# Will this change to a Trainium2 kernel pass its check?

The kernel runs 3 model parts in a row (glmedge, zamba, falcon3) on the 8 cores of one Trainium2 chip. It is written with Tile and Bass and kept as a source tree under src/, which a build step joins into one file. The check builds it, runs it in the instruction-level simulator with the race detector on, and compares the outputs with a reference. The source before the change passes.

## The change

~~~diff
--- a/src/common/consts.py
+++ b/src/common/consts.py
@@ -1,18 +1,17 @@
 from src.common.types import BF16, F32, OP
 PLAN = [
-    ("ident", "const", 0, [128, 128], BF16), ("identf", "const", 256, [128, 128], F32), ("tri", "const", 768, [128, 128], F32),
-    ("onesf", "const", 1280, [128, 128], F32), ("ones", "const", 1792, [128, 128], BF16), ("mask", "const", 2048, [128, 128], BF16),
+    ("ident", "const", 0, [128, 128], BF16), ("identf", "const", 256, [128, 128], F32), ("tri", "const", 768, [128, 128], BF16),
+    ("ones", "const", 1792, [128, 128], BF16), ("mask", "const", 2048, [128, 128], BF16),
     ("maskT", "const", 2304, [128, 128], BF16), ("perm", "const", 2560, [128, 128], BF16), ("pick", "const", 2816, [128, 8, 128], BF16),
     ("eps6", "const", 6112, [128, 1], F32), ("eps5", "const", 6144, [128, 1], F32),
 ]
-IDENT, PERM, TRI, MASKS, PICK, QM = 10, 12, 3, 5, 9, 10
+IDENT, PERM, TRI, MASKS, PICK, QM = 9, 11, 3, 5, 9, 10
 def emit(k):
     dve, pool, s, t = k.dve, k.pool, k.s, k.t
     done = lambda i: i.then_inc(s.const_dve, 1)
     made = lambda i: i.then_inc(s.const_pool, 1)
     made(pool.memset(t.identf[:], 0.0))
     done(dve.memset(t.ones[:], 1.0))
-    done(dve.memset(t.onesf[:], 1.0))
     done(dve.memset(t.mask[:], 0.0))
     done(dve.memset(t.maskT[:], 0.0))
     done(dve.memset(t.cosd[:], 1.0))
@@ -28,8 +27,8 @@
     to, of = (a[:, 0:64].rearrange("p (i two) -> p i two", two=2) for a in (t.perm, t.ident))
     done(dve.tensor_scalar(out=to[:, :, 0], in0=of[:, :, 1], scalar1=-1.0, scalar2=None, op0=OP.mult))
     done(dve.tensor_copy(to[:, :, 1], of[:, :, 0]))
-    pool.wait_ge(s.const_dve, 4)
-    made(pool.affine_select(out=t.tri[:], in_=t.onesf[:], compare_op=OP.is_ge, fill=0.0, base=0, pattern=[[1, 128]], channel_multiplier=-1))
+    pool.wait_ge(s.const_dve, 3)
+    made(pool.affine_select(out=t.tri[:], in_=t.ones[:], compare_op=OP.is_ge, fill=0.0, base=0, pattern=[[1, 128]], channel_multiplier=-1))
     made(pool.affine_select(out=t.mask[:], in_=t.mask[:], compare_op=OP.is_ge, fill=-1e30, base=0, pattern=[[-1, 128]], channel_multiplier=1))
     made(pool.affine_select(out=t.maskT[:], in_=t.maskT[:], compare_op=OP.is_ge, fill=-1e30, base=0, pattern=[[1, 128]], channel_multiplier=-1))
     made(pool.memset(t.pick[:], 0.0))
--- a/src/common/sems.py
+++ b/src/common/sems.py
@@ -8,9 +8,9 @@
     oproj_pe oproj_dve oproj_act ss_pe ss_dve
     ffn_pe ffn_dve ffn_act down_pe down_dve down_act add_pe x2_dve x2_act
     zc_dve zc_act zp_pe zu_dve dt_pe dt_dve dt_act run_pe run_dve run_tp run_act
-    cv_pe cv_act cv_dve lk_pe lk_act vd_pe vd_dve z_pe zs_dve z_dve z_act
+    cv_pe cv_act cv_dve lk_pe lk_act vd_pe vd_dve z_pe zs_dve z_dve z_act z_pool
     fd_pe fd_act fd_dve mx_pe gt_dve gt_act zo_pe zo_dve zo_act x3_dve
-    kt_pe kt_dve kt_act fx_dve fx_act fx_pool fx_pe x3_here fin_here
+    kt_pe kt_dve kt_act fx_dve fx_act fx_pe x3_here fin_here
     out_pe out_act y_sent yo_done sent told entered
     end_pe end_act end_dve end_pool
 """
--- a/src/falcon3/attend.py
+++ b/src/falcon3/attend.py
@@ -5,7 +5,7 @@
     t, s = k.t, k.s
     k.pe.wait_ge(s.const_pool, consts.QM)
     k.pe.wait_ge(s.kt_dve, 8)
-    k.pe.wait_ge(s.fx_dve, 10)
+    k.pe.wait_ge(s.fx_dve, 9)
     for i in range(4):
         for c in range(2):
             for n in range(4):
@@ -15,29 +15,29 @@
     t, s, ps = k.t, k.s, k.bank[1][:, 0:257]
     stat = [t.fstat[:, i:i + 1] for i in range(4)]
     k.dve.wait_ge(s.fx_pe, 3)
-    softmax.shift(k, ps, stat, config.SCALE, s.fx_dve, 10)
-    k.act.wait_ge(s.fx_dve, 12)
+    softmax.shift(k, ps, stat, config.SCALE, s.fx_dve, 9)
+    k.act.wait_ge(s.fx_dve, 11)
     softmax.exponent(k, t.fp[:, 0:257], ps, stat[1], stat[2], config.SCALE).then_inc(s.fx_act, 1)
-    k.dve.wait_ge(s.fx_act, 5)
-    softmax.divide(k, [(t.fp[:, 0:257], stat[3])], stat, s.fx_dve, 12)
+    k.dve.wait_ge(s.fx_act, 6)
+    softmax.divide(k, [(t.fp[:, 0:257], stat[3])], stat, s.fx_dve, 11)
 def turn(k):
     t, s = k.t, k.s
     half, row = k.bank[1].bitcast(BF16), k.bank[1][:, 128:256]
-    k.pe.wait_ge(s.fx_dve, 14)
+    k.pe.wait_ge(s.fx_dve, 13)
     for h in range(2):
         k.pe.transpose(half[:, h * 128:(h + 1) * 128], t.fp[:, h * 128:(h + 1) * 128], t.ident[:])
     k.pe.matmul(row, t.fp[:, 256:257].to_broadcast([128, 128]), t.ident[:], start=True, stop=True).then_inc(s.fx_pe, 1)
     k.dve.wait_ge(s.fx_pe, 4)
     k.dve.tensor_copy(t.fpT[:].rearrange("p h n j -> p (h n j)"), half[:, 0:256]).then_inc(s.fx_dve, 1)
     k.dve.tensor_copy(t.fpb[:].rearrange("p n j -> p (n j)"), row).then_inc(s.fx_dve, 1)
-    k.dve.wait_ge(s.fx_dve, 16)
+    k.dve.wait_ge(s.fx_dve, 15)
     wide = [128, 4, 4, 2]
     for c in range(2):
         k.dve.tensor_tensor(out=t.fnew[:, c], in0=t.fa[:, 6 + c, :].rearrange("p (n i) -> p n i", n=4).unsqueeze(3).to_broadcast(wide),
                             in1=t.fpb[:, :, 0:8].rearrange("p n (i g) -> p n i g", g=2), op=OP.mult).then_inc(s.fx_dve, 1)
 def mix(k):
     t, s, ps = k.t, k.s, k.bank[1]
-    k.pe.wait_ge(s.fx_dve, 16)
+    k.pe.wait_ge(s.fx_dve, 15)
     for i in range(2):
         k.pe.wait_ge(s.full[plan.V[i]], plan.FULL_V[i])
     for c in range(2):
@@ -47,7 +47,7 @@
                 last = k.pe.matmul(ps[:, 32 * c + 2 * b:32 * c + 2 * b + 2], cache[:, h, c * 128:(c + 1) * 128], t.fpT[:, h, b // 4, i:i + 2], start=h == 0, stop=h == 1)
     last.then_inc(s.fx_pe, 1)
     k.dve.wait_ge(s.fx_pe, 5)
-    k.dve.wait_ge(s.fx_dve, 18)
+    k.dve.wait_ge(s.fx_dve, 17)
     flat = lambda a: a.rearrange("p c n i g -> p (c n i g)")
     k.dve.tensor_tensor(out=t.fmT[:].rearrange("p c b g -> p (c b g)"), in0=flat(t.fnew[:]), in1=ps[:, 0:64], op=OP.add).then_inc(s.fx_dve, 1)
 
--- a/src/falcon3/final.py
+++ b/src/falcon3/final.py
@@ -6,11 +6,10 @@
     k.dve.wait_ge(s.fin_here, 16)
     for i in range(2):
         k.dve.tensor_tensor(out=t.fsum[:, i, :], in0=two(t.fin[:, 4 * i:4 * i + 2, :]), in1=two(t.fin[:, 4 * i + 2:4 * i + 4, :]), op=OP.add).then_inc(s.fx_dve, 1)
-    k.dve.wait_ge(s.fx_dve, 22)
+    k.dve.wait_ge(s.fx_dve, 21)
     a, b = (t.fsum[:, i, :].rearrange("p (h n i) -> p n h i", h=2, n=16) for i in range(2))
     k.dve.tensor_tensor(out=t.fy[:], in0=a, in1=b, op=OP.add).then_inc(s.fx_dve, 1)
-    k.pe.wait_ge(s.fx_dve, 23)
-    k.pe.wait_ge(s.z_dve, 3)
+    k.pe.wait_ge(s.fx_dve, 22)
     k.pe.wait_ge(s.fd_act, 12)
     for j, bank in enumerate(BANKS):
         ps = k.bank[bank].bitcast(BF16)
--- a/src/falcon3/keys.py
+++ b/src/falcon3/keys.py
@@ -5,7 +5,7 @@
     t, s, i = k.t, k.s, b // 8
     half = k.bank[b % 2].bitcast(BF16)
     if b == 0:
-        k.pe.wait_ge(s.vd_dve, 2)
+        k.pe.wait_ge(s.vd_dve, 3)
     if b % 8 == 0:
         k.pe.wait_ge(s.full[plan.K[i]], plan.FULL_K[i])
     if b > 1:
--- a/src/falcon3/oproj.py
+++ b/src/falcon3/oproj.py
@@ -3,7 +3,7 @@
 from src.falcon3 import config, plan
 def project(k):
     t, s, ps = k.t, k.s, k.bank[1]
-    k.pe.wait_ge(s.fx_dve, 19)
+    k.pe.wait_ge(s.fx_dve, 18)
     for i in range(2):
         k.pe.wait_ge(s.full[plan.O[i]], plan.FULL_O[i])
     for n in range(16):
@@ -12,7 +12,7 @@
     last.then_inc(s.fx_pe, 1)
     k.dve.wait_ge(s.fx_pe, 6)
     four = lambda a: a.rearrange("p (r m i) -> p r m i", r=8, m=2)
-    k.dve.scalar_tensor_tensor(out=four(t.part[:]), in0=t.xr[:, :, 64:96].rearrange("p r (m i) -> p r m i", m=2), scalar=config.SHARE, in1=four(ps[:, 0:256]), op0=OP.mult, op1=OP.add).then_inc(s.fx_dve, 1)
-    k.pool.wait_ge(s.fx_dve, 20)
+    k.dve.scalar_tensor_tensor(out=four(t.part[:]), in0=t.xr[:, :, 32:64].rearrange("p r (m i) -> p r m i", m=2), scalar=config.SHARE, in1=four(ps[:, 0:256]), op0=OP.mult, op1=OP.add).then_inc(s.fx_dve, 1)
+    k.pool.wait_ge(s.fx_dve, 19)
     exchange.to_all(k, t.fin[:], t.part[:], s.fin_here, s.sent)
 
--- a/src/falcon3/plan.py
+++ b/src/falcon3/plan.py
@@ -2,9 +2,9 @@
 S5, S4 = 5 * 8192, 4 * 8192
 PLAN = [
     ("kT", "keys", 0, [128, 16, 2, 258], BF16), ("qm", "keys", 16512, [128, 2, 4, 136], BF16), ("yo", "keys", 0, [32, 2048], BF16),
-    ("m_x3", "message", 16000, [128, 8, 96], BF16), ("xr", "message", 14464, [128, 8, 96], BF16),
+    ("m_x3", "message", 16000, [128, 8, 64], BF16), ("xr", "message", 14464, [128, 8, 64], BF16),
     ("fin", "weights", S4, [128, 8, 256], BF16),
-    ("sx", "weights", S5, [128, 2, 2, 16], BF16), ("rx", "weights", S5 + 3776, [128, 2, 2, 16], BF16), ("fsq", "weights", S5 + 128, [128, 2, 32], BF16), ("fss", "weights", S5 + 256, [128, 16], F32),
+    ("fsq", "weights", S5 + 3776, [128, 8, 2, 16], BF16),
     ("frs", "weights", S5 + 320, [128, 16], F32), ("fa", "weights", S5 + 384, [128, 8, 16], F32), ("ft", "weights", S5 + 896, [128, 2, 3, 16], F32),
     ("fp", "weights", S5 + 1280, [128, 258], BF16), ("fpT", "weights", S5 + 1824, [128, 2, 4, 32], BF16), ("fpb", "weights", S5 + 2336, [128, 4, 32], F32),
     ("fnew", "weights", S5 + 2848, [128, 2, 4, 4, 2], F32), ("fmT", "weights", S5 + 3104, [128, 2, 16, 2], BF16), ("fstat", "weights", S5 + 3232, [128, 4], F32),
--- a/src/falcon3/qkv.py
+++ b/src/falcon3/qkv.py
@@ -1,13 +1,17 @@
 from src.common import matmul, norm, stream, vectors
-from src.common.types import AF, AX, F32, OP
+from src.common.types import AF, OP
 from src.falcon3 import config, plan
-def statistics(k):
-    t, s = k.t, k.s
-    k.dve.wait_ge(s.x3_here, 16)
-    k.dve.tensor_reduce(out=t.fss[:], in_=t.xr[:, :, 32:64].bitcast(F32).rearrange("p r i -> p i r"), axis=AX.X, op=OP.add).then_inc(s.fx_dve, 1)
-    k.act.wait_ge(s.fx_dve, 3)
-    k.act.activation(t.frs[:], t.fss[:], AF.Ln, bias=norm.eps_tile(k, config.EPS)[:], scale=1.0 / config.FEATURES).then_inc(s.fx_act, 1)
-    k.act.wait_ge(s.fx_act, 3)
+def squares(k):
+    k.act.wait_ge(k.s.x3_here, 16)
+    k.act.activation(k.t.fsq[:].rearrange("p r m i -> p r (m i)"), k.t.xr[:, :, 32:64], AF.Square).then_inc(k.s.fx_act, 1)
+def _statistics(k):
+    t, s, ps = k.t, k.s, k.bank[5][:, 448:464]
+    k.pe.wait_ge(s.out_act, 4)
+    k.pe.wait_ge(s.fx_act, 3)
+    matmul.run(k, ps, [(t.ones[:], t.fsq[:, r, m, :]) for r in range(8) for m in range(2)]).then_inc(s.fx_pe, 1)
+    k.act.wait_ge(s.fx_pe, 1)
+    k.act.activation(t.frs[:], ps, AF.Ln, bias=norm.eps_tile(k, config.EPS)[:], scale=1.0 / config.FEATURES).then_inc(s.fx_act, 1)
+    k.act.wait_ge(s.fx_act, 4)
     k.act.activation(t.frs[:], t.frs[:], AF.Exp, scale=-0.5).then_inc(s.fx_act, 1)
 def _weights(k, name, c0, c):
     if name == "q":
@@ -25,19 +29,21 @@
     for i, (name, c0) in enumerate(config.BLOCKS):
         pairs = [(_weights(k, name, c0, c), t.xr[:, c // 2, c % 2 * 16:c % 2 * 16 + 16]) for c in range(16)]
         last = matmul.run(k, k.bank[1][:, 16 * i:16 * i + 16], pairs)
+        if i == 2:
+            _statistics(k)
     last.then_inc(s.fx_pe, 1)
 def rotate(k):
     t, s = k.t, k.s
     cos, sin = (t.vec[:, c:c + 1] for c in (vectors.COS, vectors.SIN))
     step = lambda i: i.then_inc(s.fx_dve, 1)
     k.dve.wait_ge(s.fx_pe, 2)
-    k.dve.wait_ge(s.fx_act, 4)
+    k.dve.wait_ge(s.fx_act, 5)
     step(k.dve.tensor_tensor(out=t.fa[:], in0=k.bank[1][:, 0:128].rearrange("p (n i) -> p n i", n=8), in1=t.frs[:].unsqueeze(1).to_broadcast([128, 8, 16]), op=OP.mult))
-    k.dve.wait_ge(s.fx_dve, 4)
+    k.dve.wait_ge(s.fx_dve, 3)
     lo, hi = t.fa[:, 0:3, :], t.fa[:, 3:6, :]
     step(k.dve.tensor_scalar(out=t.ft[:, 0], in0=hi, scalar1=sin, scalar2=None, op0=OP.mult))
     step(k.dve.tensor_scalar(out=t.ft[:, 1], in0=lo, scalar1=sin, scalar2=None, op0=OP.mult))
-    k.dve.wait_ge(s.fx_dve, 6)
+    k.dve.wait_ge(s.fx_dve, 5)
     k.dve.wait_ge(s.kt_act, 8)
     for c, (x, op) in enumerate(((lo, OP.subtract), (hi, OP.add))):
         q = t.qm[:, c].rearrange("p n (b s) -> p s (n b)", s=34)[:, 0:2, :]
--- a/src/falcon3/tokens.py
+++ b/src/falcon3/tokens.py
@@ -1,35 +1,17 @@
 from src.common import exchange, vectors
-from src.common.types import AF, F32, OP
+from src.common.types import OP
 def emit(k):
-    t, s, ps = k.t, k.s, k.bank[5][:, 448:480]
+    t, s = k.t, k.s
     tok = t.x3[:, :, 0:64].rearrange("p m (i two) -> p m i two", two=2)[:, :, :, 1]
-    halves = lambda a: a.rearrange("p m (h i) -> p m h i", h=2)
-    by_half = lambda a: a.rearrange("p h m i -> p m h i")
-    gain = t.vec[:, vectors.FA:vectors.FA + 2].unsqueeze(2).to_broadcast([128, 2, 32])
-    k.dve.wait_ge(s.z_pe, 3)
+    out, shape = t.m_x3[:].rearrange("p (d h) (w m i) -> p d h w m i", d=4, w=2, m=2), [128, 4, 2, 16]
+    half = lambda h: tok[:, :, 16 * h:16 * h + 16].unsqueeze(1).to_broadcast(shape)
+    gain = t.vec[:, vectors.FA:vectors.FA + 2].unsqueeze(1).unsqueeze(3).to_broadcast(shape)
     k.dve.wait_ge(s.x3_dve, 2)
-    k.dve.tensor_tensor(out=by_half(t.sx[:]), in0=halves(tok), in1=halves(gain), op=OP.mult).then_inc(s.fx_dve, 1)
-    k.act.wait_ge(s.z_pe, 3)
     k.act.wait_ge(s.x3_dve, 2)
-    k.act.activation(t.fsq[:], tok, AF.Square).then_inc(s.fx_act, 1)
-    k.pe.wait_ge(s.fx_act, 1)
-    k.pe.wait_ge(s.x3_dve, 2)
-    for m in range(2):
-        last = k.pe.matmul(ps, t.ones[:], t.fsq[:, m, :], start=m == 0, stop=m == 1)
-    last.then_inc(s.fx_pe, 1)
-    k.pool.wait_ge(s.x3_dve, 2)
-    k.pool.tensor_copy(by_half(t.rx[:]), halves(tok)).then_inc(s.fx_pool, 1)
-    out = t.m_x3[:].rearrange("p (d h) c -> p d h c", d=4)
-    four = lambda a, n: a.unsqueeze(1).to_broadcast([128, 4, 2, n])
-    flat = lambda a: a.rearrange("p h m i -> p h (m i)")
-    k.dve.wait_ge(s.fx_dve, 1)
-    k.dve.tensor_copy(out[:, :, :, 0:32], four(flat(t.sx[:]), 32)).then_inc(s.fx_dve, 1)
-    k.act.wait_ge(s.fx_pe, 1)
-    k.act.copy(out[:, :, :, 32:64].bitcast(F32), four(ps.rearrange("p (h i) -> p h i", h=2), 16)).then_inc(s.fx_act, 1)
-    k.pool.wait_ge(s.fx_pool, 1)
-    k.pool.tensor_copy(out[:, :, :, 64:96], four(flat(t.rx[:]), 32)).then_inc(s.fx_pool, 1)
+    for h in range(2):
+        k.dve.tensor_tensor(out=out[:, :, h, 0], in0=half(h), in1=gain, op=OP.mult).then_inc(s.fx_dve, 1)
+        k.act.copy(out[:, :, h, 1], half(h)).then_inc(s.fx_act, 1)
     k.pool.wait_ge(s.fx_dve, 2)
     k.pool.wait_ge(s.fx_act, 2)
-    k.pool.wait_ge(s.fx_pool, 2)
     exchange.to_each(k, t.xr[:], t.m_x3[:], s.x3_here, s.sent)
 
--- a/src/schedule.py
+++ b/src/schedule.py
@@ -68,73 +68,74 @@
     project.spread(k, 2)
     project.scale(k, 2)
     project.gate_scale(k, 1)
+    for part in range(2):
+        project.gate(k, 2, part)
     down.store(k, 2)
     dt.run(k)
+    project.gate_scale(k, 2)
     for i in range(4):
         conv.convolve(k, i)
+        if i:
+            project.gate_tanh(k, i - 1)
     dt.turn(k)
     for i in range(4, 6):
         conv.convolve(k, i)
+    k.act.preload_act_table_set(norm.TABLE)
     link.products(k)
 def zamba_back(k):
     turn = lambda *which: [keys.turn(k, i) for i in which]
+    project.gate_silu(k, 0)
     for g in range(2):
         scan.fade(k, 0, g, 0)
-    for r in range(3):
-        link.values(k, r)
-    project.gate_silu(k, 0)
-    for part in range(2):
-        project.gate(k, 2, part)
-    scan.mix(k, 0, 0)
-    scan.mix(k, 0, 1)
-    project.gate_scale(k, 2)
+    link.values(k, 0)
+    scan.fade(k, 1, 0, 0)
+    for g in range(2):
+        scan.mix(k, 0, g)
     gate.emit(k, 0)
-    for r in range(2):
-        scan.fade(k, 1, 0, r)
-        turn(r)
+    link.values(k, 1)
+    scan.fade(k, 1, 0, 1)
     zoproj.project(k, 0, FRONT)
     gate.sums(k, 0)
     zoproj.project(k, 0, REAR)
+    project.gate_silu(k, 1)
+    link.values(k, 2)
+    for r in range(2):
+        scan.fade(k, 1, 1, r)
+    for g in range(2):
+        scan.mix(k, 1, g)
+    gate.emit(k, 1)
+    turn(0, 1, 2, 3)
     for b in range(3):
         outputs.arrived(k, 0, b)
-    for r in range(2):
-        scan.fade(k, 1, 1, r)
-        turn(2 + r)
-    project.gate_silu(k, 1)
-    project.gate_silu(k, 2)
-    k.act.preload_act_table_set(norm.TABLE)
-    scan.mix(k, 1, 0)
-    scan.mix(k, 1, 1)
-    gate.emit(k, 1)
-    turn(4, 5, 6, 7, 8, 9, 10, 11)
+    zoproj.project(k, 1, FRONT)
+    gate.sums(k, 1)
     zoproj.add(k, 0)
     tokens.emit(k)
-    zoproj.project(k, 1, FRONT)
+    zoproj.project(k, 1, REAR)
+    project.gate_silu(k, 2)
     for r in range(3):
         scan.fade(k, 2, 0, r)
-        turn(12 + r)
-    turn(15)
-    gate.sums(k, 1)
-    zoproj.project(k, 1, REAR)
-    fqkv.statistics(k)
+        turn(4 + 2 * r, 5 + 2 * r)
+    zoproj.store(k, 0)
+    turn(10, 11, 12, 13, 14, 15)
+    fqkv.squares(k)
     fqkv.project(k)
-    fqkv.rotate(k)
-    zoproj.store(k, 0)
     scan.mix(k, 2, 0)
     scan.fade(k, 2, 1, 0)
+    fqkv.rotate(k)
+    scan.fade(k, 2, 1, 1)
     attend.scores(k)
     attend.weigh(k)
-    for r in (1, 2):
-        scan.fade(k, 2, 1, r)
+    scan.fade(k, 2, 1, 2)
+    attend.turn(k)
     scan.mix(k, 2, 1)
+    attend.mix(k)
     gate.emit(k, 2)
-    attend.turn(k)
-    attend.mix(k)
     zoproj.project(k, 2, FRONT)
     gate.sums(k, 2)
-    outputs.arrived(k, 1, 0)
     zoproj.project(k, 2, REAR)
     foproj.project(k)
+    outputs.arrived(k, 1, 0)
     zoproj.add(k, 1)
     zoproj.store(k, 1)
     zoproj.add(k, 2)
--- a/src/zamba/conv.py
+++ b/src/zamba/conv.py
@@ -4,8 +4,8 @@
     t, s = k.t, k.s
     k.pe.wait_ge(s.zu_dve, 6)
     k.pe.wait_ge(s.ss_dve, 6)
-    if i == 1:
-        k.pe.wait_ge(s.zs_dve, 2)
+    if i < 2:
+        k.pe.wait_ge(s.zs_dve, 2 + i)
     if i < 2:
         q = slice(64 * i, 64 * i + 64)
         ps = k.bank[6 + i][0:64, 0:384]
--- a/src/zamba/dt.py
+++ b/src/zamba/dt.py
@@ -26,16 +26,21 @@
     k.dve.wait_ge(s.dt_dve, 4)
     k.dve.wait_ge(s.zc_act, 1)
     k.dve.scalar_tensor_tensor(out=t.da[:], in0=t.dt[:], scalar=-1.0, in1=t.ea[:].unsqueeze(1).to_broadcast([128, 3, 8]), op0=OP.mult, op1=OP.mult).then_inc(s.dt_dve, 1)
+    for i, (out, one, other) in enumerate(((t.dp[:, :, 0], t.da, None), (t.dr[:], t.da, t.dp[:, :, 0]), (t.dp[:, :, 1], t.dr, None), (t.dp[:, :, 2], t.dr, t.dp[:, :, 1]))):
+        k.dve.wait_ge(s.dt_dve, 5 + i)
+        ins = k.dve.tensor_copy(out, one[:]) if other is None else k.dve.tensor_tensor(out=out, in0=one[:], in1=other, op=OP.subtract)
+        ins.then_inc(s.dt_dve, 1)
     k.dve.tensor_scalar(out=t.dh[:], in0=t.dt[:], scalar1=config.HALF, scalar2=None, op0=OP.mult).then_inc(s.dt_dve, 1)
 def run(k):
     t, s, ps = k.t, k.s, k.bank[4]
-    k.pe.wait_ge(s.dt_dve, 5)
+    k.pe.wait_ge(s.dt_dve, 9)
     for b in range(3):
-        for r in range(b + 1):
-            last = k.pe.matmul(ps[:, 32 + 8 * b:40 + 8 * b], t.tri[:] if r == b else t.onesf[:], t.da[:, r, :], start=r == 0, stop=r == b)
+        pairs = [(t.tri[:] if r == b else t.ones[:], t.dp[:, r, i]) for r in range(b + 1) for i in range(3)]
+        last = matmul.run(k, ps[:, 32 + 8 * b:40 + 8 * b], pairs)
     last.then_inc(s.run_pe, 1)
     sums, parts = ps[:, 32:56].rearrange("p (b h) -> p b h", b=3), t.split[:, 0]
     k.dve.wait_ge(s.run_pe, 1)
+    k.dve.wait_ge(s.dt_dve, 10)
     k.dve.tensor_copy(parts[:, :, 0:8], sums).then_inc(s.run_dve, 1)
     k.dve.wait_ge(s.run_dve, 1)
     k.dve.tensor_tensor(out=t.dr[:], in0=sums, in1=parts[:, :, 0:8], op=OP.subtract).then_inc(s.run_dve, 1)
--- a/src/zamba/gate.py
+++ b/src/zamba/gate.py
@@ -2,27 +2,17 @@
 from src.common.types import AF, F32, OP
 from src.zamba import config
 def emit(k, b):
-    t, s, cols = k.t, k.s, slice(b * 128, (b + 1) * 128)
-    four = lambda a: a.rearrange("p (j t) -> p j t", j=4)
-    wide = lambda a: a.unsqueeze(2).to_broadcast([128, 4, 128])
-    k.dve.wait_ge(s.zc_dve, 26)
-    k.dve.wait_ge(s.cv_pe, 6)
-    k.dve.wait_ge(s.gt_dve, 4 * b)
-    k.dve.tensor_tensor(out=four(t.skipv[:]), in0=t.uT[:, :, cols], in1=wide(t.skip[:]), op=OP.mult).then_inc(s.gt_dve, 1)
+    t, s = k.t, k.s
     k.dve.wait_ge(s.mx_pe, 2 * b + 2)
-    k.dve.wait_ge(s.gt_dve, 4 * b + 1)
-    k.dve.tensor_tensor(out=t.ga[:], in0=k.bank[4][:], in1=t.skipv[:], op=OP.add).then_inc(s.gt_dve, 1)
-    k.dve.wait_ge(s.gt_dve, 4 * b + 2)
-    k.dve.wait_ge(s.z_dve, b + 1)
-    k.dve.wait_ge(s.gt_act, b)
-    k.dve.tensor_tensor(out=t.gg[:], in0=t.ga[:], in1=t.sz[:, b % 2, :], op=OP.mult).then_inc(s.gt_dve, 1)
-    k.dve.wait_ge(s.gt_dve, 4 * b + 3)
+    k.dve.wait_ge(s.z_pool, b + 1)
     if b == 0:
         k.dve.wait_ge(s.sent, 16 * 9)
     elif b == 2:
         k.dve.wait_ge(s.zo_pe, 4)
-    k.dve.tensor_tensor(out=t.mg[:, b % 2], in0=four(t.gg[:]), in1=wide(t.go[:]), op=OP.mult).then_inc(s.gt_dve, 1)
-    k.act.wait_ge(s.gt_dve, 4 * b + 3)
+    k.dve.tensor_tensor(out=t.mg[:, b % 2].rearrange("p j t -> p (j t)"), in0=k.bank[4][:], in1=t.zg[:, b, :], op=OP.mult).then_inc(s.gt_dve, 1)
+    k.dve.wait_ge(s.gt_act, b)
+    k.dve.tensor_tensor(out=t.gg[:], in0=k.bank[4][:], in1=t.zs[:, b, :], op=OP.mult).then_inc(s.gt_dve, 1)
+    k.act.wait_ge(s.gt_dve, 2 * b + 2)
     k.act.wait_ge(s.ss_pe, 6 + b)
     k.act.activation(t.gq[:].rearrange("p j t -> p (j t)"), t.gg[:], AF.Square, scale=config.HALF).then_inc(s.gt_act, 1)
 def sums(k, b):
@@ -31,11 +21,10 @@
     if b == 0:
         k.pe.wait_ge(s.bc_act, 9)
         k.pe.wait_ge(s.out_act, 3)
+    elif b == 1:
+        k.pe.wait_ge(s.ss_dve, 7)
     else:
-        k.pe.wait_ge(s.bc_act, 10)
-        k.pe.wait_ge(s.x3_dve, 1)
-        k.pe.wait_ge(s.fx_act, 2)
-        k.pe.wait_ge(s.out_act, 2 + b)
+        k.pe.wait_ge(s.fx_act, 4)
     norm.partial(k, k.t.gq[:], ps)
     k.dve.wait_ge(s.ss_pe, 7 + b)
     k.dve.wait_ge(s.part_sent[(3 + b) % 2], 16 * ((3 + b) // 2))
--- a/src/zamba/link.py
+++ b/src/zamba/link.py
@@ -10,14 +10,15 @@
         k.act.wait_ge(s.lk_pe, (1, 3, 3)[r])
         k.act.activation(t.link[:, r, r * 128:], places[r], AF.Copy, scale=config.HALF * config.HALF).then_inc(s.lk_act, 1)
 def values(k, r):
-    t, s, half = k.t, k.s, k.bank[(0, 1, 4)[r]].bitcast(BF16)
+    t, s, half = k.t, k.s, k.bank[r % 2].bitcast(BF16)
+    k.pe.wait_ge(s.vd_dve, r // 2)
     k.pe.wait_ge(s.cv_dve, 6)
     k.pe.wait_ge(s.run_act, 2)
     for b in range(4):
         last = k.pe.transpose(half[:, b * 128:(b + 1) * 128], t.uT[:, b, r * 128:(r + 1) * 128], t.ident[:])
     last.then_inc(s.vd_pe, 1)
     k.dve.wait_ge(s.vd_pe, r + 1)
-    k.dve.wait_ge(s.dt_dve, 6)
+    k.dve.wait_ge(s.dt_dve, 10)
     k.dve.tensor_tensor(out=t.vd[:, r, :].rearrange("p (h e) -> p h e", e=64), in0=half[:, 0:512].rearrange("p (h e) -> p h e", e=64),
                         in1=t.dh[:, r, :].unsqueeze(2).to_broadcast([128, 8, 64]), op=OP.mult).then_inc(s.vd_dve, 1)
 
--- a/src/zamba/oproj.py
+++ b/src/zamba/oproj.py
@@ -7,8 +7,7 @@
         for i in range(2):
             k.pe.wait_ge(s.full[plan.O[i]], plan.FULL_O[i])
         k.pe.wait_ge(s.lk_act, 3)
-    k.pe.wait_ge(s.gt_dve, 4 * b + 4)
-    k.pe.wait_ge(s.zs_dve, 3)
+    k.pe.wait_ge(s.gt_dve, 2 * b + 1)
     weights = lambda j: stream.view(k, plan.O[j // 2], 2, 2048)[:, j % 2, :]
     partial.groups(k, 3 + b, b, span, (6, 7), weights, [t.mg[:, b % 2, j, :] for j in range(4)], (s.zo_pe, s.zo_act, s.zo_dve))
     if span[-1] < 3:
@@ -24,8 +23,7 @@
     k.act.wait_ge(s.recv[exchange.ZPART][b], 16)
     norm.gathered(k, 9 + b, exchange.sums(k, exchange.ZPART, b), config.INNER, config.EPS)
     k.pe.wait_ge(s.recv[exchange.ZPART][b], 16)
-    k.pe.wait_ge(s.ss_dve, (7, 9, 9)[b])
-    k.pe.wait_ge(s.out_act, 3 + b)
+    k.pe.wait_ge(*((s.ss_dve, 8), (s.ss_dve, 9), (s.out_act, 5))[b])
     partial.add(k, exchange.ZPART, b, ps[:, 0:256])
     norm.spread(k, 9 + b, 5, 27 + 3 * b, first=256)
     k.dve.wait_ge(s.bc_act, 10 + b)
@@ -35,7 +33,6 @@
     k.dve.tensor_tensor(out=t.x3[:, :, cols], in0=t.zy[:], in1=t.x2[:, :, cols], op=OP.add).then_inc(s.x3_dve, 1)
 def store(k, b):
     k.pe.wait_ge(k.s.x3_dve, 2 * b + 2)
-    k.pe.wait_ge(k.s.ss_dve, (8, 9, 9)[b])
     outputs.turn(k, 1, b, k.t.x3, k.bank[5][:])
     outputs.send(k, 1, b)
 
--- a/src/zamba/plan.py
+++ b/src/zamba/plan.py
@@ -1,8 +1,7 @@
 from src.common.types import BF16, F32
 PLAN = [
-    ("diag", "scratch", 0, [128, 5, 4, 128], BF16), ("sz", "scratch", 2048, [128, 2, 512], BF16),
-    ("zs", "gather", 20576, [128, 2, 512], BF16),
-    ("skipv", "scratch", 4096, [128, 512], BF16),
+    ("diag", "scratch", 0, [128, 5, 4, 128], BF16), ("zs", "gather", 20576, [128, 3, 512], BF16),
+    ("dp", "scratch", 21248, [128, 3, 3, 8], BF16), ("dskip", "scratch", 22016, [128, 4, 128], BF16), ("zg", "scratch", 24064, [128, 3, 512], BF16),
     ("u", "scratch", 5120, [128, 5, 388], BF16), ("pz", "scratch", 5120, [128, 4, 512], BF16),
     ("uT", "scratch", 9216, [128, 4, 384], BF16), ("pg", "scratch", 12288, [64, 2, 384], BF16), ("link", "scratch", 13824, [128, 3, 384], BF16),
     ("vd", "scratch", 16128, [128, 3, 512], BF16), ("ez", "scratch", 19200, [128, 2, 512], BF16),
@@ -10,7 +9,7 @@
     ("zy", "state", 3072, [128, 2, 128], F32), ("nrun", "state", 4096, [128, 384], BF16), ("th", "state", 4864, [128, 512], BF16),
     ("dx", "state", 5888, [128, 3, 8], F32), ("dl", "state", 5984, [128, 3, 8], F32), ("dt", "state", 6080, [128, 3, 8], F32),
     ("dh", "state", 6176, [128, 3, 8], F32), ("da", "state", 6272, [128, 3, 8], F32), ("dr", "state", 6368, [128, 3, 8], F32),
-    ("split", "state", 6464, [128, 2, 3, 24], BF16), ("ea", "state", 6752, [128, 8], F32), ("skip", "state", 6784, [128, 4], BF16),
+    ("split", "state", 6464, [128, 2, 3, 24], BF16), ("ea", "state", 6752, [128, 8], F32), ("skip", "state", 6784, [128, 4], F32),
     ("go", "state", 6816, [128, 4], BF16), ("run", "state", 6848, [128, 384], BF16),
     ("mg", "message", 0, [128, 2, 4, 128], BF16),
     ("x3", "message", 12928, [128, 2, 384], BF16),
--- a/src/zamba/prep.py
+++ b/src/zamba/prep.py
@@ -22,6 +22,9 @@
         rows = slice(64 * i, 64 * i + 64)
         made(k.dve.tensor_scalar(out=t.skip[rows, :], in0=heads[rows, :, i], scalar1=config.HALF, scalar2=None, op0=OP.mult))
     made(k.dve.tensor_scalar(out=t.go[:], in0=t.vec[:, vectors.GO:vectors.GO + 4], scalar1=config.HALF, scalar2=None, op0=OP.mult))
+    k.dve.wait_ge(s.zc_dve, 25)
+    for j in range(4):
+        made(k.dve.tensor_scalar(out=t.dskip[:, j, :], in0=t.ident[:], scalar1=t.skip[:, j:j + 1], scalar2=None, op0=OP.mult))
     k.act.wait_ge(s.x2_dve, 7)
     k.act.activation(t.ea[:], t.heads[:, 1, :], AF.Exp).then_inc(s.zc_act, 1)
 
--- a/src/zamba/project.py
+++ b/src/zamba/project.py
@@ -1,6 +1,7 @@
 from src.common import exchange, matmul, norm, stream
 from src.common.types import AF, OP
 from src.zamba import config, plan
+GATE = (7, 6, 7)
 def _weights(k, slots, c, cols):
     return stream.view(k, slots[c // 8], 8, 512)[:, c % 8, cols]
 def _x(k, c, b):
@@ -44,32 +45,28 @@
         if b == 0:
             for i in range(2):
                 k.pe.wait_ge(s.full[plan.Z[i]], plan.FULL_Z[i])
-        k.pe.wait_ge(s.x2_dve, 4)
-        k.pe.wait_ge(s.ss_dve, 5)
-        k.pe.wait_ge(s.zs_dve, b)
-        if b == 2:
-            k.pe.wait_ge(s.lk_act, 3)
+        k.pe.wait_ge(s.x2_dve, (4, 7, 4)[b])
+        k.pe.wait_ge(s.ss_dve, (5, 6, 5)[b])
+        k.pe.wait_ge(s.zs_dve, b // 2)
     for j in (2 * part, 2 * part + 1):
-        last = matmul.run(k, k.bank[7][:, j * 128:(j + 1) * 128], [(_weights(k, plan.Z, c, slice(j * 128, j * 128 + 128)), _x(k, c, b)) for c in range(16)])
+        last = matmul.run(k, k.bank[GATE[b]][:, j * 128:(j + 1) * 128], [(_weights(k, plan.Z, c, slice(j * 128, j * 128 + 128)), _x(k, c, b)) for c in range(16)])
     if part:
         last.then_inc(s.z_pe, 1)
+def _four(a):
+    return a.rearrange("p (j t) -> p j t", j=4)
 def gate_scale(k, b):
     t, s = k.t, k.s
     k.dve.wait_ge(s.z_pe, b + 1)
     k.dve.wait_ge(s.x2_dve, 9)
-    if b == 2:
-        k.dve.wait_ge(s.z_dve, 1)
-    k.dve.tensor_tensor(out=t.zs[:, b % 2, :].rearrange("p (j t) -> p j t", j=4), in0=k.bank[7].rearrange("p (j t) -> p j t", j=4),
-                        in1=t.bc[:, b, :].unsqueeze(1).to_broadcast([128, 4, 128]), op=OP.mult).then_inc(s.zs_dve, 1)
+    k.dve.tensor_tensor(out=_four(t.zs[:, b, :]), in0=_four(k.bank[GATE[b]]), in1=t.bc[:, b, :].unsqueeze(1).to_broadcast([128, 4, 128]), op=OP.mult).then_inc(s.zs_dve, 1)
+def gate_tanh(k, b):
+    k.act.wait_ge(k.s.zs_dve, b + 1)
+    k.act.activation(k.t.zg[:, b, :], k.t.zs[:, b, :], AF.Tanh, scale=config.HALF).then_inc(k.s.z_act, 1)
 def gate_silu(k, b):
     t, s = k.t, k.s
-    k.act.wait_ge(s.zs_dve, b + 1)
-    k.act.wait_ge(s.cv_dve, 6)
-    k.act.wait_ge(s.z_dve, b)
-    k.act.activation(t.th[:], t.zs[:, b % 2, :], AF.Tanh, scale=config.HALF).then_inc(s.z_act, 1)
     k.dve.wait_ge(s.z_act, b + 1)
-    k.dve.wait_ge(s.cv_pe, 6)
-    if b == 2:
-        k.dve.wait_ge(s.gt_dve, 3)
-    k.dve.scalar_tensor_tensor(out=t.sz[:, b % 2, :], in0=t.th[:], scalar=1.0, in1=t.zs[:, b % 2, :], op0=OP.add, op1=OP.mult).then_inc(s.z_dve, 1)
+    k.dve.scalar_tensor_tensor(out=t.zs[:, b, :], in0=t.zg[:, b, :], scalar=1.0, in1=t.zs[:, b, :], op0=OP.add, op1=OP.mult).then_inc(s.z_dve, 1)
+    k.pool.wait_ge(s.z_dve, b + 1)
+    k.pool.wait_ge(s.zc_dve, 26)
+    k.pool.tensor_tensor(out=_four(t.zg[:, b, :]), in0=_four(t.zs[:, b, :]), in1=t.go[:].unsqueeze(2).to_broadcast([128, 4, 128]), op=OP.mult).then_inc(s.z_pool, 1)
 
--- a/src/zamba/scan.py
+++ b/src/zamba/scan.py
@@ -36,14 +36,17 @@
 def mix(k, b, g):
     t, s = k.t, k.s
     if g == 0:
-        k.pe.wait_ge(s.vd_dve, 3)
-        if b > 0:
-            k.pe.wait_ge(s.gt_dve, 4 * b - 2)
+        k.pe.wait_ge(s.zc_dve, 30)
+        k.pe.wait_ge(s.cv_dve, 6)
+        k.pe.wait_ge(s.vd_dve, b + 1)
+        k.pe.wait_ge(s.gt_dve, 2 * b)
+        for j in range(4):
+            k.pe.matmul(k.bank[4][:, j * 128:(j + 1) * 128], t.dskip[:, j, :], t.uT[:, j, b * 128:(b + 1) * 128], start=j == 0, stop=False)
     k.pe.wait_ge(s.fd_dve, tile(b, g, b) + 1)
     for i in range(4):
         h = 4 * g + i
         out = k.bank[4][64 * (h % 2):64 * (h % 2) + 64, h // 2 * 128:h // 2 * 128 + 128]
         for r in range(b + 1):
-            last = k.pe.matmul(out, t.vd[:, r, h * 64:(h + 1) * 64], t.pz[:, tile(b, g, r) % 4, i * 128:(i + 1) * 128], start=r == 0, stop=r == b)
+            last = k.pe.matmul(out, t.vd[:, r, h * 64:(h + 1) * 64], t.pz[:, tile(b, g, r) % 4, i * 128:(i + 1) * 128], start=False, stop=h >= 6 and r == b)
     last.then_inc(s.mx_pe, 1)
 
~~~

## Review

The diff moves link.values from banks (0, 1, 4) to banks r % 2 and interleaves it with scan.fade and scan.mix. This look at src/zamba/link.py asks which banks link.products fills, which engine reads them, and whether values waits for those reads before it writes bank 0 or bank 1.

~~~text
$ cat -n src/zamba/link.py | sed -n '1,30p'
1	from src.common.types import AF, BF16, OP
2	from src.zamba import config
3	def products(k):
4	    t, s = k.t, k.s
5	    k.pe.wait_ge(s.cv_dve, 2)
6	    places = [k.bank[6][:, 0:384], k.bank[7][:, 0:256], k.bank[7][:, 256:384]]
7	    for r in range(3):
8	        k.pe.matmul(places[r], t.pg[:, 0, r * 128:(r + 1) * 128], t.pg[:, 1, r * 128:], start=True, stop=True).then_inc(s.lk_pe, 1)
9	    for r in range(3):
10	        k.act.wait_ge(s.lk_pe, (1, 3, 3)[r])
11	        k.act.activation(t.link[:, r, r * 128:], places[r], AF.Copy, scale=config.HALF * config.HALF).then_inc(s.lk_act, 1)
12	def values(k, r):
13	    t, s, half = k.t, k.s, k.bank[(0, 1, 4)[r]].bitcast(BF16)
14	    k.pe.wait_ge(s.cv_dve, 6)
15	    k.pe.wait_ge(s.run_act, 2)
16	    for b in range(4):
17	        last = k.pe.transpose(half[:, b * 128:(b + 1) * 128], t.uT[:, b, r * 128:(r + 1) * 128], t.ident[:])
18	    last.then_inc(s.vd_pe, 1)
19	    k.dve.wait_ge(s.vd_pe, r + 1)
20	    k.dve.wait_ge(s.dt_dve, 6)
21	    k.dve.tensor_tensor(out=t.vd[:, r, :].rearrange("p (h e) -> p h e", e=64), in0=half[:, 0:512].rearrange("p (h e) -> p h e", e=64),
22	                        in1=t.dh[:, r, :].unsqueeze(2).to_broadcast([128, 8, 64]), op=OP.mult).then_inc(s.vd_dve, 1)
~~~

Lines 6 to 11 show link.products filling banks 6 and 7 with ACT reading them; values writes its bank after cv_dve 6 and run_act 2, which says nothing yet of scan.fade. The diff now interleaves scan.fade and scan.mix with values. Which banks and pz tiles does scan.fade use, and what do its waits order?

~~~text
$ cat -n src/zamba/scan.py | sed -n '1,50p'
1	from src.common import consts
2	from src.common.types import AF, OP
3	def tile(b, g, r):
4	    return (b + 1) * (b + g) + r
5	def group_of(q):
6	    b = 0 if q < 2 else 1 if q < 6 else 2
7	    return 2 * b + (q - b * (b + 1)) // (b + 1)
8	def fade(k, b, g, r):
9	    t, s, q = k.t, k.s, tile(b, g, r)
10	    ps, cols, row = k.bank[2 + q % 2], slice(b * 128, b * 128 + 128), slice(r * 128, r * 128 + 128)
11	    if q == 0:
12	        k.pe.wait_ge(s.run_act, 2)
13	        k.pe.wait_ge(s.const_pool, consts.PICK)
14	    if q < 2:
15	        k.pe.wait_ge(s.cv_dve, 5 + q)
16	    else:
17	        k.pe.wait_ge(s.fd_act, q - 1)
18	    for i in range(4):
19	        pick, out = t.pick[:, 4 * g + i, :], ps[:, i * 128:(i + 1) * 128]
20	        k.pe.matmul(out, pick, t.run[:, cols], start=True, stop=False)
21	        last = k.pe.matmul(out, t.nrun[:, row], pick, start=False, stop=r < b)
22	        if r == b:
23	            last = k.pe.matmul(out, t.ident[:], t.maskT[:], start=False, stop=True)
24	    last.then_inc(s.fd_pe, 1)
25	    k.act.wait_ge(s.fd_pe, q + 1)
26	    k.act.wait_ge(s.fd_dve, max(q - 1, 0))
27	    k.act.activation(t.ez[:, q % 2, :], ps[:], AF.Exp).then_inc(s.fd_act, 1)
28	    k.dve.wait_ge(s.fd_act, q + 1)
29	    k.dve.wait_ge(s.lk_act, 3)
30	    if q < 4:
31	        k.dve.wait_ge(s.cv_pe, 6)
32	    else:
33	        k.dve.wait_ge(s.mx_pe, group_of(q - 4) + 1)
34	    k.dve.tensor_tensor(out=t.pz[:, q % 4, :].rearrange("p (i t) -> p i t", i=4), in0=t.ez[:, q % 2, :].rearrange("p (i t) -> p i t", i=4),
35	                        in1=t.link[:, r, cols].unsqueeze(1).to_broadcast([128, 4, 128]), op=OP.mult).then_inc(s.fd_dve, 1)
36	def mix(k, b, g):
37	    t, s = k.t, k.s
38	    if g == 0:
39	        k.pe.wait_ge(s.vd_dve, 3)
40	        if b > 0:
41	            k.pe.wait_ge(s.gt_dve, 4 * b - 2)
42	    k.pe.wait_ge(s.fd_dve, tile(b, g, b) + 1)
43	    for i in range(4):
44	        h = 4 * g + i
45	        out = k.bank[4][64 * (h % 2):64 * (h % 2) + 64, h // 2 * 128:h // 2 * 128 + 128]
46	        for r in range(b + 1):
47	            last = k.pe.matmul(out, t.vd[:, r, h * 64:(h + 1) * 64], t.pz[:, tile(b, g, r) % 4, i * 128:(i + 1) * 128], start=r == 0, stop=r == b)
48	    last.then_inc(s.mx_pe, 1)
~~~

Scan lines 10, 27 and 45 show fade in banks 2 and 3 with ACT reads counted by fd_act, and mix in bank 4, so values in banks 0 and 1 meets neither. The diff enlarges zs in gather and adds dp, dskip and zg in scratch, and enlarges and moves fsq in weights. Which tiles and region sizes lie at those byte offsets?

~~~text
$ grep -rnE '"(scratch|gather)"|"weights", S5|scratch *[=:]|gather *[=:]|"fsum"|"fy"|REGION' src
src/common/arena.py:15:REGIONS = {
src/common/arena.py:16:    "const": (CONST, STATE), "state": (STATE, MESSAGE), "message": (MESSAGE, GATHER), "gather": (GATHER, WEIGHTS),
src/common/arena.py:17:    "weights": (WEIGHTS, KEYS), "keys": (KEYS, SCRATCH), "scratch": (SCRATCH, END),
src/common/arena.py:23:            low, high = REGIONS[region]
src/common/stream.py:6:    ("late", "gather", exchange.SPARE, [128, SLOT_BYTES // 2], BF16),
src/common/vectors.py:6:    ("wdtn", "scratch", 22016, [16, 1024], BF16), ("cosn", "const", 5664, [128, 3, 32], BF16), ("sinn", "const", 5856, [128, 3, 32], BF16), ("xown", "state", 12288, [128, 3, 256], BF16),
src/common/exchange.py:10:    ("g_mix", "gather", 0, [128, 3, 8, 256], BF16), ("g_x2", "gather", 0, [128, 3, 8, 258], BF16),
src/common/exchange.py:11:    ("g_x1", "gather", 12384, [128, 3, 8, 258], BF16), ("g_part", "gather", 24768, [128, 3, 8, 258], BF16),
src/zamba/plan.py:3:    ("diag", "scratch", 0, [128, 5, 4, 128], BF16), ("sz", "scratch", 2048, [128, 2, 512], BF16),
src/zamba/plan.py:4:    ("zs", "gather", 20576, [128, 2, 512], BF16),
src/zamba/plan.py:5:    ("skipv", "scratch", 4096, [128, 512], BF16),
src/zamba/plan.py:6:    ("u", "scratch", 5120, [128, 5, 388], BF16), ("pz", "scratch", 5120, [128, 4, 512], BF16),
src/zamba/plan.py:7:    ("uT", "scratch", 9216, [128, 4, 384], BF16), ("pg", "scratch", 12288, [64, 2, 384], BF16), ("link", "scratch", 13824, [128, 3, 384], BF16),
src/zamba/plan.py:8:    ("vd", "scratch", 16128, [128, 3, 512], BF16), ("ez", "scratch", 19200, [128, 2, 512], BF16),
src/glmedge/plan.py:3:    ("x", "gather", 12384, [128, 3, 2048], BF16), ("xg", "gather", 24768, [128, 16, 384], BF16),
src/glmedge/plan.py:8:    ("tables", "scratch", 0, [128, 2, 384], F32), ("raw", "scratch", 3072, [128, 2, 3, 128], BF16),
src/glmedge/plan.py:9:    ("ra", "scratch", 5632, [128, 3, 128], F32), ("rb", "scratch", 7168, [128, 3, 128], F32), ("rot", "scratch", 8704, [128, 3, 384], BF16),
src/glmedge/plan.py:10:    ("v", "scratch", 11008, [128, 3, 128], BF16),
src/glmedge/plan.py:11:    ("gs", "scratch", 0, [128, 2, 768], F32), ("silu", "scratch", 12800, [128, 3, 768], F32),
src/glmedge/plan.py:12:    ("sq", "scratch", 11776, [128, 2, 2, 128], BF16),
src/falcon3/plan.py:7:    ("sx", "weights", S5, [128, 2, 2, 16], BF16), ("rx", "weights", S5 + 3776, [128, 2, 2, 16], BF16), ("fsq", "weights", S5 + 128, [128, 2, 32], BF16), ("fss", "weights", S5 + 256, [128, 16], F32),
src/falcon3/plan.py:8:    ("frs", "weights", S5 + 320, [128, 16], F32), ("fa", "weights", S5 + 384, [128, 8, 16], F32), ("ft", "weights", S5 + 896, [128, 2, 3, 16], F32),
src/falcon3/plan.py:9:    ("fp", "weights", S5 + 1280, [128, 258], BF16), ("fpT", "weights", S5 + 1824, [128, 2, 4, 32], BF16), ("fpb", "weights", S5 + 2336, [128, 4, 32], F32),
src/falcon3/plan.py:10:    ("fnew", "weights", S5 + 2848, [128, 2, 4, 4, 2], F32), ("fmT", "weights", S5 + 3104, [128, 2, 16, 2], BF16), ("fstat", "weights", S5 + 3232, [128, 4], F32),
src/falcon3/plan.py:11:    ("part", "weights", S5 + 3264, [128, 256], BF16), ("fsum", "keys", 4096, [128, 2, 512], F32), ("fy", "keys", 8192, [128, 16, 2, 16], BF16),
~~~

Printed offsets give g_x1 in gather from 12384 and wdtn in scratch at 22016, where dskip starts; zs at 20576 lies inside g_x1; the region sizes were not shown. This look at src/common/exchange.py asks what g_x1 and g_part hold late in the run, which slots ZPART uses, and where SPARE starts.

~~~text
$ cat -n src/common/exchange.py | sed -n '1,75p'
1	from src.common.types import BF16, F32, GROUPS, I32
2	MIX, X1, PART, X2, ZPART = range(5)
3	KIND = ("mix", "x1", "part", "x2", "zpart")
4	TO_EACH = (False, False, True, False, True)
5	WIDTH = (256, 258, 258, 258, 258)
6	BYTES = 3 * 3 * 8 * 258 * 2
7	SPARE = 12384
8	CREDITS = 2
9	PLAN = [
10	    ("g_mix", "gather", 0, [128, 3, 8, 256], BF16), ("g_x2", "gather", 0, [128, 3, 8, 258], BF16),
11	    ("g_x1", "gather", 12384, [128, 3, 8, 258], BF16), ("g_part", "gather", 24768, [128, 3, 8, 258], BF16),
12	    ("m_mix", "message", 0, [128, 3, 256], BF16), ("m_x1", "message", 1536, [128, 3, 258], BF16),
13	    ("m_x2", "message", 3104, [128, 3, 258], BF16), ("m_part", "message", 4672, [128, 2, 8, 258], BF16),
14	]
15	def place(k, kind, b):
16	    return (k.t.g_mix, k.t.g_x1, k.t.g_part, k.t.g_x2, k.t.g_part)[kind][:, b]
17	def sums(k, kind, b):
18	    return place(k, kind, b)[:, :, 256:258].bitcast(F32).rearrange("p r o -> p (r o)")
19	def enter(k):
20	    k.pool.remote_sem_update_broadcast(k.s.entered, k.s.told, bir_kernel_barrier=GROUPS)
21	def to_all(k, out, message, here, sent):
22	    k.pool.remote_dma_broadcast_einops(out.bitcast(I32), message.bitcast(I32), remote_sem=here, local_sem=sent, repeat="R p c -> S p R c")
23	def to_columns(k, out, message, here, sent):
24	    k.pool.remote_dma_broadcast_einops(out.bitcast(I32), message.bitcast(I32), remote_sem=here, local_sem=sent, repeat="R p c -> S p (R c)")
25	def to_each(k, out, message, here, sent):
26	    k.pool.remote_dma_broadcast_einops(out.bitcast(I32), message.bitcast(I32), remote_sem=here, local_sem=sent, rearrange="R p S c -> S p R c")
27	def send(k, kind, b, message, sent):
28	    out, here = place(k, kind, b)[:, :, 0:message.shape[-1]], k.s.recv[kind][b]
29	    if TO_EACH[kind]:
30	        to_each(k, out, message, here, sent)
31	    else:
32	        to_all(k, out, message, here, sent)
33	def tell(k, c, kind):
34	    k.pool.remote_sem_update_broadcast(k.s.credit[c], k.s.told, release=[place(k, kind, b) for b in range(3)])
~~~

Exchange lines 7 and 11 put SPARE at 12384 and g_x1 there; ZPART goes to g_part at 24768, beyond the new end of zs, 20576 + 3072 = 23648. dskip shares 22016 with wdtn and onesf is removed. Who reads wdtn, who uses onesf, tri, and the const_dve counts, and where does scratch end?

~~~text
$ grep -rnE 'wdtn|onesf|t\.tri|IDENT|PERM\b|const_dve, [0-9]|fx_pool|SCRATCH|END =|x1_pe|t\.(th|sz|skipv)\b|import .*matmul|\.fx_dve, [0-9]+\)$' src
src/common/clock.py:2:    k.pe.wait_ge(k.s.const_dve, 1)
src/common/partial.py:1:from src.common import exchange, matmul
src/common/arena.py:7:FIRST, END = 16512, 229344
src/common/arena.py:14:SCRATCH = KEYS + 18720
src/common/arena.py:17:    "weights": (WEIGHTS, KEYS), "keys": (KEYS, SCRATCH), "scratch": (SCRATCH, END),
src/common/consts.py:4:    ("onesf", "const", 1280, [128, 128], F32), ("ones", "const", 1792, [128, 128], BF16), ("mask", "const", 2048, [128, 128], BF16),
src/common/consts.py:8:IDENT, PERM, TRI, MASKS, PICK, QM = 10, 12, 3, 5, 9, 10
src/common/consts.py:11:    done = lambda i: i.then_inc(s.const_dve, 1)
src/common/consts.py:15:    done(dve.memset(t.onesf[:], 1.0))
src/common/consts.py:27:    dve.wait_ge(s.const_dve, IDENT)
src/common/consts.py:31:    pool.wait_ge(s.const_dve, 4)
src/common/consts.py:32:    made(pool.affine_select(out=t.tri[:], in_=t.onesf[:], compare_op=OP.is_ge, fill=0.0, base=0, pattern=[[1, 128]], channel_multiplier=-1))
src/common/vectors.py:6:    ("wdtn", "scratch", 22016, [16, 1024], BF16), ("cosn", "const", 5664, [128, 3, 32], BF16), ("sinn", "const", 5856, [128, 3, 32], BF16), ("xown", "state", 12288, [128, 3, 256], BF16),
src/common/vectors.py:32:    put(t.wdtn[:], ins["zamba_w_dt"].rearrange("(k p) c -> k (p c)", k=16))
src/common/vectors.py:38:    of = k.t.wdtn[:].rearrange("k (p c) -> k c p", c=8)
src/common/sems.py:13:    kt_pe kt_dve kt_act fx_dve fx_act fx_pool fx_pe x3_here fin_here
src/zamba/project.py:1:from src.common import exchange, matmul, norm, stream
src/zamba/project.py:69:    k.act.activation(t.th[:], t.zs[:, b % 2, :], AF.Tanh, scale=config.HALF).then_inc(s.z_act, 1)
src/zamba/project.py:74:    k.dve.scalar_tensor_tensor(out=t.sz[:, b % 2, :], in0=t.th[:], scalar=1.0, in1=t.zs[:, b % 2, :], op0=OP.add, op1=OP.mult).then_inc(s.z_dve, 1)
src/zamba/dt.py:1:from src.common import exchange, matmul
src/zamba/dt.py:35:            last = k.pe.matmul(ps[:, 32 + 8 * b:40 + 8 * b], t.tri[:] if r == b else t.onesf[:], t.da[:, r, :], start=r == 0, stop=r == b)
src/zamba/gate.py:11:    k.dve.tensor_tensor(out=four(t.skipv[:]), in0=t.uT[:, :, cols], in1=wide(t.skip[:]), op=OP.mult).then_inc(s.gt_dve, 1)
src/zamba/gate.py:14:    k.dve.tensor_tensor(out=t.ga[:], in0=k.bank[4][:], in1=t.skipv[:], op=OP.add).then_inc(s.gt_dve, 1)
src/zamba/gate.py:18:    k.dve.tensor_tensor(out=t.gg[:], in0=t.ga[:], in1=t.sz[:, b % 2, :], op=OP.mult).then_inc(s.gt_dve, 1)
src/zamba/conv.py:19:    th = (t.th, t.ga)[i % 2][0:ps.shape[0], 0:384]
src/glmedge/ffn.py:1:from src.common import exchange, matmul, norm, stream
src/glmedge/qkv.py:1:from src.common import consts, matmul, stream
src/glmedge/qkv.py:33:    k.pe.wait_ge(s.const_dve, consts.PERM)
src/glmedge/prep.py:21:        k.pe.wait_ge(s.const_dve, consts.IDENT)
src/glmedge/prep.py:40:    k.act.wait_ge(k.s.const_dve, consts.IDENT)
src/glmedge/oproj.py:1:from src.common import exchange, matmul, norm, stream, vectors
src/falcon3/tokens.py:11:    k.dve.tensor_tensor(out=by_half(t.sx[:]), in0=halves(tok), in1=halves(gain), op=OP.mult).then_inc(s.fx_dve, 1)
src/falcon3/tokens.py:21:    k.pool.tensor_copy(by_half(t.rx[:]), halves(tok)).then_inc(s.fx_pool, 1)
src/falcon3/tokens.py:25:    k.dve.wait_ge(s.fx_dve, 1)
src/falcon3/tokens.py:26:    k.dve.tensor_copy(out[:, :, :, 0:32], four(flat(t.sx[:]), 32)).then_inc(s.fx_dve, 1)
src/falcon3/tokens.py:29:    k.pool.wait_ge(s.fx_pool, 1)
src/falcon3/tokens.py:30:    k.pool.tensor_copy(out[:, :, :, 64:96], four(flat(t.rx[:]), 32)).then_inc(s.fx_pool, 1)
src/falcon3/tokens.py:31:    k.pool.wait_ge(s.fx_dve, 2)
src/falcon3/tokens.py:33:    k.pool.wait_ge(s.fx_pool, 2)
src/falcon3/final.py:8:        k.dve.tensor_tensor(out=t.fsum[:, i, :], in0=two(t.fin[:, 4 * i:4 * i + 2, :]), in1=two(t.fin[:, 4 * i + 2:4 * i + 4, :]), op=OP.add).then_inc(s.fx_dve, 1)
(65 lines in all)
~~~

The 40 lines shown name onesf only in consts and dt.py, which imports matmul, and show vectors line 38 viewing wdtn; 25 further lines were cut, and the number for END was given as 229344. Where in src/schedule.py do the wdtn turn, prep, the gates, the down stage and the bank 6 users stand in order?

~~~text
$ cat -n src/schedule.py | sed -n '22,100p'
22	    vectors.angles(k)
23	    stream.emit(k, [q])
24	    small = vectors.load(k)
25	    for load in (o, gate):
26	        stream.emit(k, [load])
27	        next(small)
28	    vectors.taps(k)
29	    k.pid = k.sp.partition_id()
30	    for kind, b in ((exchange.MIX, 0), (exchange.MIX, 1), (exchange.X1, 0), (exchange.MIX, 2), (exchange.X1, 1)):
31	        k.sp.wait_ge(k.s.recv[kind][b], 16)
32	    for layer_loads in (loads.late, zloads.pair, zloads.early, floads.keys, zloads.last, floads.loads, floads.last):
33	        stream.emit(k, layer_loads(k))
34	    k.act.preload_act_table_set(norm.TABLE)
35	    exchange.enter(k)
36	    consts.emit(k)
37	    prep.gain(k)
38	def zamba_front(k):
39	    project.statistics(k, 0)
40	    project.project(k, 0, 0)
41	    down.hand_over(k, 1)
42	    project.project(k, 0, 1)
43	    dt.project(k, 0)
44	    project.spread(k, 0)
45	    project.scale(k, 0)
46	    project.gate(k, 0, 0)
47	    down.add(k, 2)
48	    down.tell(k)
49	    project.gate(k, 0, 1)
50	    down.hand_over(k, 2)
51	    for b in range(2):
52	        down.store(k, b)
53	    project.statistics(k, 1)
54	    for part in range(2):
55	        project.project(k, 1, part)
56	    dt.project(k, 1)
57	    project.spread(k, 1)
58	    project.scale(k, 1)
59	    zprep.factors(k)
60	    project.gate_scale(k, 0)
61	    for part in range(2):
62	        project.gate(k, 1, part)
63	    project.statistics(k, 2)
64	    for part in range(2):
65	        project.project(k, 2, part)
66	    dt.project(k, 2)
67	    dt.softplus(k)
68	    project.spread(k, 2)
69	    project.scale(k, 2)
70	    project.gate_scale(k, 1)
71	    down.store(k, 2)
72	    dt.run(k)
73	    for i in range(4):
74	        conv.convolve(k, i)
75	    dt.turn(k)
76	    for i in range(4, 6):
77	        conv.convolve(k, i)
78	    link.products(k)
79	def zamba_back(k):
80	    turn = lambda *which: [keys.turn(k, i) for i in which]
81	    for g in range(2):
82	        scan.fade(k, 0, g, 0)
83	    for r in range(3):
84	        link.values(k, r)
85	    project.gate_silu(k, 0)
86	    for part in range(2):
87	        project.gate(k, 2, part)
88	    scan.mix(k, 0, 0)
89	    scan.mix(k, 0, 1)
90	    project.gate_scale(k, 2)
91	    gate.emit(k, 0)
92	    for r in range(2):
93	        scan.fade(k, 1, 0, r)
94	        turn(r)
95	    zoproj.project(k, 0, FRONT)
96	    gate.sums(k, 0)
97	    zoproj.project(k, 0, REAR)
98	    for b in range(3):
99	        outputs.arrived(k, 0, b)
100	    for r in range(2):
~~~

Schedule lines 38 to 78 place zprep.factors before dt.project(k, 2), and the diff puts gate(k, 2) ahead of down.store(k, 2); the wdtn turn and the banks were not shown. zg now ends at scratch offset 24064 + 3072 = 27136. Does src/common/arena.py leave that much room, and does it refuse anything else?

~~~text
$ cat -n src/common/arena.py | sed -n '1,45p'
1	from types import SimpleNamespace
2	from src.common.types import BF16, F32
3	from src.common import consts, exchange, norm, outputs, stream, vectors
4	from src.falcon3 import plan as falcon3
5	from src.glmedge import plan as glmedge
6	from src.zamba import plan as zamba
7	FIRST, END = 16512, 229344
8	CONST = FIRST
9	STATE = CONST + 7168
10	MESSAGE = STATE + 14080
11	GATHER = MESSAGE + 17536
12	WEIGHTS = GATHER + exchange.BYTES
13	KEYS = WEIGHTS + stream.LATE * stream.SLOT_BYTES
14	SCRATCH = KEYS + 18720
15	REGIONS = {
16	    "const": (CONST, STATE), "state": (STATE, MESSAGE), "message": (MESSAGE, GATHER), "gather": (GATHER, WEIGHTS),
17	    "weights": (WEIGHTS, KEYS), "keys": (KEYS, SCRATCH), "scratch": (SCRATCH, END),
18	}
19	def place(nc):
20	    tensors, placed = SimpleNamespace(), []
21	    for plan in (consts.PLAN, vectors.PLAN, norm.PLAN, exchange.PLAN, stream.PLAN, outputs.PLAN, glmedge.PLAN, zamba.PLAN, falcon3.PLAN):
22	        for name, region, first, shape, dtype in plan:
23	            low, high = REGIONS[region]
24	            size = 2 if dtype == BF16 else 4
25	            for n in shape[1:]:
26	                size *= n
27	            assert low + first + size <= high, (name, low + first + size - high)
28	            tensor = nc.alloc_sbuf_tensor_at(name, shape, dtype, offset=low + first)
29	            setattr(tensors, name, tensor)
30	            placed.append(tensor)
31	    return tensors, placed
32	def banks(nc):
33	    psum = nc.alloc_psum_tensor("psum", [128, 8, 512], F32)
34	    return psum, [psum[:, i, :] for i in range(8)]
~~~

Arena lines 7 to 29 assert only region limits: wdtn to 24064 already fits, so LATE is at most 11, and with 11 slots zg at 27136 still ends below END. Open: dskip over wdtn, the new gate in bank 6, and bank 7 or 5 reuse. Which lines of src use each bank and the wdtn result?

~~~text
$ grep -rnE 'k\.bank\[|bank\[\(|BANKS =|wdt\b|of\[|vectors\.[a-z_]+\(k|outputs\.turn' src
src/schedule.py:18:    vectors.gain(k)
src/schedule.py:22:    vectors.angles(k)
src/schedule.py:24:    small = vectors.load(k)
src/schedule.py:28:    vectors.taps(k)
src/common/clock.py:6:        k.pe.matmul(k.bank[bank][:, 0:128], k.t.ones[:], k.t.ones[:], start=True, stop=True)
src/common/norm.py:20:    t, s, ps = k.t, k.s, k.bank[bank][:, first:first + 128 * count]
src/common/partial.py:7:        ps, before = k.bank[banks[i % len(banks)]], i - len(banks)
src/common/consts.py:29:    done(dve.tensor_scalar(out=to[:, :, 0], in0=of[:, :, 1], scalar1=-1.0, scalar2=None, op0=OP.mult))
src/common/consts.py:30:    done(dve.tensor_copy(to[:, :, 1], of[:, :, 0]))
src/common/vectors.py:5:    ("gain", "const", 5312, [128, 16], BF16), ("gainf", "const", 5344, [128, 16], F32), ("wdt", "const", 5408, [128, 16, 8], BF16),
src/common/vectors.py:40:        k.pe.transpose(steps[:, c * 16:(c + 1) * 16], of[:, c, :], k.t.ident[0:16, 0:16])
src/zamba/link.py:6:    places = [k.bank[6][:, 0:384], k.bank[7][:, 0:256], k.bank[7][:, 256:384]]
src/zamba/link.py:13:    t, s, half = k.t, k.s, k.bank[(0, 1, 4)[r]].bitcast(BF16)
src/zamba/project.py:21:        matmul.run(k, k.bank[b % 2][:, j * 128:(j + 1) * 128], [(_weights(k, plan.V, c, slice(j * 128, j * 128 + 128)), _x(k, c, b)) for c in range(16)])
src/zamba/project.py:24:        matmul.run(k, k.bank[2 + b % 2][:, 0:128], [(w[:, c, :], _x(k, c, b)) for c in range(16)]).then_inc(s.zp_pe, 1)
src/zamba/project.py:39:    k.dve.tensor_tensor(out=t.u[:, 0:4, cols], in0=k.bank[b % 2][:].rearrange("p (j t) -> p j t", j=4), in1=t.bc[:, b, :].unsqueeze(1).to_broadcast([128, 4, 128]), op=OP.mult).then_inc(s.zu_dve, 1)
src/zamba/project.py:40:    k.dve.tensor_tensor(out=t.u[:, 4, cols], in0=k.bank[2 + b % 2][:, 0:128], in1=t.bc[:, b, :], op=OP.mult).then_inc(s.zu_dve, 1)
src/zamba/project.py:53:        last = matmul.run(k, k.bank[7][:, j * 128:(j + 1) * 128], [(_weights(k, plan.Z, c, slice(j * 128, j * 128 + 128)), _x(k, c, b)) for c in range(16)])
src/zamba/project.py:62:    k.dve.tensor_tensor(out=t.zs[:, b % 2, :].rearrange("p (j t) -> p j t", j=4), in0=k.bank[7].rearrange("p (j t) -> p j t", j=4),
src/zamba/dt.py:10:    pairs = [(x[:, c // 2, c % 2 * 128:c % 2 * 128 + 128], k.t.wdt[:, c, :]) for c in range(16)]
src/zamba/dt.py:11:    matmul.run(k, k.bank[4][:, 8 * b:8 * b + 8], pairs).then_inc(s.dt_pe, 1)
src/zamba/dt.py:17:        k.dve.scalar_tensor_tensor(out=t.dx[:, b, :], in0=k.bank[4][:, 8 * b:8 * b + 8], scalar=t.rs[:, 6 + b:7 + b], in1=t.heads[:, 0, :], op0=OP.mult, op1=OP.add).then_inc(s.dt_dve, 1)
src/zamba/dt.py:31:    t, s, ps = k.t, k.s, k.bank[4]
src/zamba/dt.py:49:    t, s, half = k.t, k.s, k.bank[4][:].bitcast(BF16)
src/zamba/gate.py:14:    k.dve.tensor_tensor(out=t.ga[:], in0=k.bank[4][:], in1=t.skipv[:], op=OP.add).then_inc(s.gt_dve, 1)
src/zamba/gate.py:29:    s, ps = k.s, k.bank[5][:, 384 + b:385 + b]
src/zamba/conv.py:11:        ps = k.bank[6 + i][0:64, 0:384]
src/zamba/conv.py:14:        ps = k.bank[i - 2][:, 0:384]
src/zamba/loads.py:8:        out.append((slot, free[i], [(to[:, a:a + 4, :], of[:, 8 * i + a:8 * i + a + 4, :]) for a in (0, 4)]))
src/zamba/loads.py:22:        out.append((slot, (k.s.ffn_pe, 12), [(to[:, j], of[:, 2 * i + j]) for j in range(2)]))
src/zamba/scan.py:10:    ps, cols, row = k.bank[2 + q % 2], slice(b * 128, b * 128 + 128), slice(r * 128, r * 128 + 128)
src/zamba/scan.py:45:        out = k.bank[4][64 * (h % 2):64 * (h % 2) + 64, h // 2 * 128:h // 2 * 128 + 128]
src/zamba/oproj.py:23:    t, s, cols, ps = k.t, k.s, slice(b * 128, (b + 1) * 128), k.bank[5]
src/zamba/oproj.py:39:    outputs.turn(k, 1, b, k.t.x3, k.bank[5][:])
src/glmedge/down.py:22:    t, s, cols, ps = k.t, k.s, slice(b * 128, (b + 1) * 128), k.bank[6 + b % 2]
src/glmedge/down.py:37:    s, ps = k.s, k.bank[6 + b % 2]
src/glmedge/down.py:50:    outputs.turn(k, 0, b, k.t.x2, k.bank[5][:])
src/glmedge/order.py:21:    vectors.own(k)
src/glmedge/attention.py:11:        ps, u = k.bank[6 + h], 2 * b + h
src/glmedge/attention.py:22:        softmax.exponent(k, t.p[:, u, :n], k.bank[6 + u % 2][:, :n], t.stat[:, 1, u:u + 1], t.stat[:, 2, u:u + 1], config.SCALE).then_inc(s.att_act, 1)
(75 lines in all)
~~~

The lines show wdt read by dt.project, with no wait printed, and down.add and down.hand_over in bank 6 + b % 2, so b = 2 meets the new gate(1) there. The changed scan.mix starts bank 4 with start only for j == 0. Do docs say whether a start flag covers the whole bank or the written columns?

~~~text
$ grep -rnE 'start *=|start flag|[Zz]ero.region|pending|stop *=|accumulation group|accumulat(e|ing|ion).*(bank|PSUM)' docs
(library or docs, not printed)
~~~

The PSUM page answers: a start clears the written flags over the whole bank for the quadrants it writes, and a start-free matmul overwrites where a flag is still clear and adds where it is set, so after the start at j == 0 the other skip blocks of mix overwrite their own columns. The bank list put down.add and hand_over in bank 6 for b = 2. Which reads there must finish before gate(1), and do x2_dve 7 and ss_dve 6 mark them?

~~~text
$ cat -n src/glmedge/down.py | sed -n '14,55p'
14	    weights = lambda j: stream.view(k, plan.WD[j // 2], 2, 2048)[:, j % 2, :]
15	    features = [t.hid[:, j, b * 128:(b + 1) * 128] for j in range(6)]
16	    partial.groups(k, b, b, span, (0, 1, 2), weights, features, (s.down_pe, s.down_act, s.down_dve))
17	    if span[-1] == 3:
18	        k.pool.wait_ge(s.down_act, 2 * b + 2)
19	        k.pool.wait_ge(s.down_dve, 2 * b + 2)
20	        exchange.send(k, exchange.PART, b, t.m_part[:, b % 2, :, 0:256], s.part_sent[b % 2])
21	def add(k, b):
22	    t, s, cols, ps = k.t, k.s, slice(b * 128, (b + 1) * 128), k.bank[6 + b % 2]
23	    k.pe.wait_ge(s.recv[exchange.PART][b], 16)
24	    k.pe.wait_ge(s.ffn_dve, ffn.read(5, 1))
25	    if b == 2:
26	        k.pe.wait_ge(s.ss_dve, 4)
27	    partial.add(k, exchange.PART, b, ps[:, 0:256]).then_inc(s.add_pe, 1)
28	    k.dve.wait_ge(s.add_pe, b + 1)
29	    k.dve.tensor_tensor(out=t.x2[:, :, cols], in0=ps[:, 0:256].rearrange("p (m t) -> p m t", m=2), in1=t.x1[:, :, cols], op=OP.add).then_inc(s.x2_dve, 1)
30	    k.dve.wait_ge(s.x2_dve, 3 * b + 1)
31	    for m in range(2):
32	        k.dve.tensor_scalar(out=t.m_x2[:, b, m * 128:(m + 1) * 128], in0=t.x2[:, m, cols], scalar1=t.vec[:, vectors.ZA + m:vectors.ZA + m + 1], scalar2=None, op0=OP.mult).then_inc(s.x2_dve, 1)
33	    k.act.wait_ge(s.x2_dve, 3 * b + 1)
34	    k.act.wait_ge(s.ss_pe, (2, 3, 4)[b])
35	    k.act.activation(t.sq[:, b % 2], t.x2[:, :, cols], AF.Square).then_inc(s.x2_act, 1)
36	def hand_over(k, b):
37	    s, ps = k.s, k.bank[6 + b % 2]
38	    k.pe.wait_ge(s.x2_act, b + 1)
39	    norm.partial(k, k.t.sq[:, b % 2], ps[:, 256:257])
40	    norm.attach(k, 4 + b, ps[:, 256:257], k.t.m_x2[:, b, 256:])
41	    if b == 0:
42	        k.pool.wait_ge(s.credit[0], 16)
43	    k.pool.wait_ge(s.ss_dve, 4 + b)
44	    k.pool.wait_ge(s.x2_dve, 3 * b + 3)
45	    exchange.send(k, exchange.X2, b, k.t.m_x2[:, b, :], s.sent)
46	def store(k, b):
47	    k.pe.wait_ge(k.s.bc_act, (7, 7, 9)[b])
48	    k.pe.wait_ge(k.s.out_act, b)
49	    k.pe.wait_ge(k.s.x2_dve, 3 * b + 1)
50	    outputs.turn(k, 0, b, k.t.x2, k.bank[5][:])
51	    k.pool.wait_ge(k.s.recv[exchange.X2][2], 16)
52	    outputs.send(k, 0, b)
53	def tell(k):
54	    k.pool.wait_ge(k.s.add_pe, 3)
55	    exchange.tell(k, 1, exchange.PART)
~~~

Down lines 22 to 43 answer: the DVE add from bank 6 advances x2_dve to 7, and ss_dve 6 follows the partial at column 256, so gate(1) waits for both. The diff also counts zc_dve 25, 26 and 30; it changes no load of a slot. How many zc_dve increments precede skip and go, and which counts free the slots?

~~~text
$ grep -rnE 'zc_dve|made\(|free|^    for |^        for |_pe, [0-9]+\)|^    if b == 0|rows = slice' src/zamba
src/zamba/link.py:7:    for r in range(3):
src/zamba/link.py:8:        k.pe.matmul(places[r], t.pg[:, 0, r * 128:(r + 1) * 128], t.pg[:, 1, r * 128:], start=True, stop=True).then_inc(s.lk_pe, 1)
src/zamba/link.py:9:    for r in range(3):
src/zamba/link.py:16:    for b in range(4):
src/zamba/link.py:18:    last.then_inc(s.vd_pe, 1)
src/zamba/project.py:20:    for j in (2 * part, 2 * part + 1):
src/zamba/project.py:24:        matmul.run(k, k.bank[2 + b % 2][:, 0:128], [(w[:, c, :], _x(k, c, b)) for c in range(16)]).then_inc(s.zp_pe, 1)
src/zamba/project.py:26:    if b == 0:
src/zamba/project.py:36:    k.dve.wait_ge(s.zc_dve, 21)
src/zamba/project.py:52:    for j in (2 * part, 2 * part + 1):
src/zamba/project.py:55:        last.then_inc(s.z_pe, 1)
src/zamba/project.py:71:    k.dve.wait_ge(s.cv_pe, 6)
src/zamba/dt.py:6:    if b == 0:
src/zamba/dt.py:11:    matmul.run(k, k.bank[4][:, 8 * b:8 * b + 8], pairs).then_inc(s.dt_pe, 1)
src/zamba/dt.py:14:    k.dve.wait_ge(s.dt_pe, 3)
src/zamba/dt.py:16:    for b in range(3):
src/zamba/dt.py:33:    for b in range(3):
src/zamba/dt.py:34:        for r in range(b + 1):
src/zamba/dt.py:36:    last.then_inc(s.run_pe, 1)
src/zamba/dt.py:38:    k.dve.wait_ge(s.run_pe, 1)
src/zamba/dt.py:51:    for i in range(2):
src/zamba/dt.py:52:        for b in range(3):
src/zamba/dt.py:56:    k.act.wait_ge(s.zc_dve, 26)
src/zamba/dt.py:57:    for i, to in enumerate((t.run, t.nrun)):
src/zamba/gate.py:8:    k.dve.wait_ge(s.zc_dve, 26)
src/zamba/gate.py:9:    k.dve.wait_ge(s.cv_pe, 6)
src/zamba/gate.py:20:    if b == 0:
src/zamba/gate.py:23:        k.dve.wait_ge(s.zo_pe, 4)
src/zamba/gate.py:31:    if b == 0:
src/zamba/conv.py:16:    for j, (lhsT, rhs) in enumerate(steps):
src/zamba/conv.py:18:    last.then_inc(s.cv_pe, 1)
src/zamba/conv.py:24:    k.dve.wait_ge(s.ss_pe, 6)
src/zamba/loads.py:4:def _halves(k, slots, of, free):
src/zamba/loads.py:6:    for i, slot in enumerate(slots):
src/zamba/loads.py:8:        out.append((slot, free[i], [(to[:, a:a + 4, :], of[:, 8 * i + a:8 * i + a + 4, :]) for a in (0, 4)]))
src/zamba/loads.py:13:    return [(plan.PG, (k.s.oproj_pe, 3), [(to[:, :, 64 * i:64 * i + 64], u[:, :, bass.ds(group * 64 + c, 64)]) for i, c in enumerate((4096, 4352))])]
src/zamba/loads.py:17:    return _halves(k, plan.V, u[:, :, bass.ds(k.pid * 512, 512)], ((s.qkv_pe, 3), (s.ffn_pe, 6))) + _halves(k, plan.Z, z, (None, None))
src/zamba/loads.py:20:    for i, slot in enumerate(plan.O):
src/zamba/loads.py:22:        out.append((slot, (k.s.ffn_pe, 12), [(to[:, j], of[:, 2 * i + j]) for j in range(2)]))
src/zamba/scan.py:18:    for i in range(4):
(59 lines in all)
~~~

Loads lines 17 and 22 tie the V slots to qkv_pe and ffn_pe and the O slots to ffn_pe, and give the Z slots no count; only counts 21 and 26 of zc_dve were shown, not the terms, because prep was cut off. Which lines make up zc_dve, which waits guard bank 1 in the falcon project after the key turns, and does another file wait on old gt_dve or dt_dve counts?

~~~text
$ grep -rnE 'x3_here|kt_(dve|act|pe),|BANKS|wait_ge\(s\.gt_dve|made\(k|made = lambda|dt_dve, [6-9]|zc_dve|heads\[rows|for .* in range\((5|8|20)\)|z_dve, 3' src
src/common/partial.py:25:    for r in range(8):
src/common/arena.py:34:    return psum, [psum[:, i, :] for i in range(8)]
src/common/consts.py:12:    made = lambda i: i.then_inc(s.const_pool, 1)
src/common/vectors.py:39:    for c in range(8):
src/common/sems.py:10:    zc_dve zc_act zp_pe zu_dve dt_pe dt_dve dt_act run_pe run_dve run_tp run_act
src/common/sems.py:13:    kt_pe kt_dve kt_act fx_dve fx_act fx_pool fx_pe x3_here fin_here
src/zamba/link.py:20:    k.dve.wait_ge(s.dt_dve, 6)
src/zamba/project.py:36:    k.dve.wait_ge(s.zc_dve, 21)
src/zamba/project.py:73:        k.dve.wait_ge(s.gt_dve, 3)
src/zamba/dt.py:56:    k.act.wait_ge(s.zc_dve, 26)
src/zamba/gate.py:8:    k.dve.wait_ge(s.zc_dve, 26)
src/zamba/gate.py:10:    k.dve.wait_ge(s.gt_dve, 4 * b)
src/zamba/gate.py:13:    k.dve.wait_ge(s.gt_dve, 4 * b + 1)
src/zamba/gate.py:15:    k.dve.wait_ge(s.gt_dve, 4 * b + 2)
src/zamba/gate.py:19:    k.dve.wait_ge(s.gt_dve, 4 * b + 3)
src/zamba/gate.py:25:    k.act.wait_ge(s.gt_dve, 4 * b + 3)
src/zamba/scan.py:41:            k.pe.wait_ge(s.gt_dve, 4 * b - 2)
src/zamba/prep.py:6:    made = lambda i: i.then_inc(s.zc_dve, 1)
src/zamba/prep.py:9:    for b in range(5):
src/zamba/prep.py:12:            made(k.dve.tensor_scalar(out=t.diag[:, b, j, :], in0=t.ident[:], scalar1=t.vec[:, col:col + 1], scalar2=None, op0=OP.mult))
src/zamba/prep.py:13:    made(k.dve.memset(t.u[:, :, 0:4], 0.0))
src/zamba/prep.py:16:    made = lambda i: i.then_inc(s.zc_dve, 1)
src/zamba/prep.py:18:    made(k.dve.memset(t.run[:], 0.0))
src/zamba/prep.py:19:    made(k.dve.memset(t.nrun[:], 0.0))
src/zamba/prep.py:23:        made(k.dve.tensor_scalar(out=t.skip[rows, :], in0=heads[rows, :, i], scalar1=config.HALF, scalar2=None, op0=OP.mult))
src/zamba/prep.py:24:    made(k.dve.tensor_scalar(out=t.go[:], in0=t.vec[:, vectors.GO:vectors.GO + 4], scalar1=config.HALF, scalar2=None, op0=OP.mult))
src/zamba/oproj.py:10:    k.pe.wait_ge(s.gt_dve, 4 * b + 4)
src/glmedge/ffn.py:5:BANKS = ((4, 6), (7, 3), (0, 1), (4, 6), (7, 3), (4, 6))
src/glmedge/ffn.py:36:        last = matmul.run(k, k.bank[BANKS[f][half]][:, j * 128:(j + 1) * 128], pairs, first, end)
src/glmedge/ffn.py:51:        of = blocks(k.bank[BANKS[f][half]][:, 0:384], 3)
src/glmedge/prep.py:4:BANKS = (0, 1, 6, 7)
src/glmedge/prep.py:25:        n, half = 4 * b + g, k.bank[BANKS[g]][:].bitcast(BF16)
src/falcon3/tokens.py:34:    exchange.to_each(k, t.xr[:], t.m_x3[:], s.x3_here, s.sent)
src/falcon3/final.py:2:BANKS = (0, 1, 2, 3)
src/falcon3/final.py:13:    k.pe.wait_ge(s.z_dve, 3)
src/falcon3/final.py:15:    for j, bank in enumerate(BANKS):
src/falcon3/loads.py:27:        out.append((slot, ((k.s.kt_pe, 16), (k.s.x3_here, 16))[i], [(to[:, a], w[:, 2 * i + a, :]) for a in (0, 1)]))
src/falcon3/attend.py:7:    k.pe.wait_ge(s.kt_dve, 8)
src/falcon3/qkv.py:6:    k.dve.wait_ge(s.x3_here, 16)
src/falcon3/qkv.py:18:    k.pe.wait_ge(s.x3_here, 16)
(49 lines in all)
~~~

With the pre-change 21 plus run and nrun, skip takes 24 and 25, go 26, and dskip 27 to 30. The printed gt_dve waits are all rewritten or removed by the diff. Falcon loads line 27 frees slots on kt_pe 16, then x3_here 16. The guard of bank 1 in falcon project was not shown beyond x3_here; nine lines were cut. Does the changed kernel pass?

## Verdict

1. The change moves gates earlier, folds skip into bank 4 through dskip, splits da into three BF16 parts and shortens the x3 message.
2. Memory: zs ends at 20576 + 3072 = 23648, below g_part at 24768. wdtn's end at 24064 already fits, so LATE is at most 11 slots and zg's end at 27136 fits. dskip overlies wdtn; its PE turn likely precedes dt.project(0) and factors, though no printed wait shows it.
3. Banks: gate(1) enters bank 6 after x2_dve 7 and ss_dve 6, matching down.py 22 to 43. conv 0 and 1 wait for zs_dve 2 and 3. values(2) reuses bank 0 after vd_dve 1, and turn(0) waits for vd_dve 3. zoproj waits for lk_act 3.
4. Bank 4: start clears flags across the bank in the quadrants written, and the start at j == 0 writes all 128 partitions, so it serves all columns. mix waits for gt_dve 2b, after both reads.
5. Counts: skip is 24 and 25, go 26, dskip 30; dh is dt_dve 10; fx_dve and fx_act shift consistently.
6. Slots: turns 4 to 15 now follow tokens, but the kt_pe 16 wait stands before x3_here 16 in loads line 27, likely on one queue. Z reads finish before gate_scale(2), which precedes tokens on DVE.
7. Heaviest risk: bank 1 between turn 15 and falcon project. That wait was not printed, so it stays open; the old order also lacked another visible cover, so it likely exists. The kernel likely passes.

Forecast: passes.

## The check

~~~text
tile_stack_glmedge_zamba_falcon3.py: 46 modules, 1637 lines
Relative error of output 0 in the simulator: 4.443e-03
Relative error of output 1 in the simulator: 6.694e-03
Relative error of output 2 in the simulator: 7.747e-03
1 passed
~~~

## What the pass rests on

The kernel passed with relative errors of at most 7.747e-03. The new order puts gate(2) in bank 7 ahead of the convolutions, with down.store(2) and dt.run between them, and DVE reads it in gate_scale(2) only after dt.run. Does conv.py hold any wait besides zs_dve 2 + i that would keep convolution 1 out of bank 7?

~~~text
$ cat -n src/zamba/conv.py | sed -n '1,36p'
1	from src.common.types import AF, OP
2	from src.zamba import config
3	def convolve(k, i):
4	    t, s = k.t, k.s
5	    k.pe.wait_ge(s.zu_dve, 6)
6	    k.pe.wait_ge(s.ss_dve, 6)
7	    if i < 2:
8	        k.pe.wait_ge(s.zs_dve, 2 + i)
9	    if i < 2:
10	        q = slice(64 * i, 64 * i + 64)
11	        ps = k.bank[6 + i][0:64, 0:384]
12	        steps = [(t.diag[q, 4, j, q], t.u[q, 4, 1 + j:385 + j]) for j in range(4)]
13	    else:
14	        ps = k.bank[i - 2][:, 0:384]
15	        steps = [(t.diag[:, i - 2, j, :], t.u[:, i - 2, 1 + j:385 + j]) for j in range(4)]
16	    for j, (lhsT, rhs) in enumerate(steps):
17	        last = k.pe.matmul(ps, lhsT, rhs, start=j == 0, stop=j == 3)
18	    last.then_inc(s.cv_pe, 1)
19	    th = (t.th, t.ga)[i % 2][0:ps.shape[0], 0:384]
20	    k.act.wait_ge(s.cv_pe, i + 1)
21	    k.act.wait_ge(s.cv_dve, max(i - 1, 0))
22	    k.act.activation(th, ps, AF.Tanh, scale=config.HALF).then_inc(s.cv_act, 1)
23	    k.dve.wait_ge(s.cv_act, i + 1)
24	    k.dve.wait_ge(s.ss_pe, 6)
25	    out = t.pg[:, i, :] if i < 2 else t.uT[:, i - 2, :]
26	    k.dve.scalar_tensor_tensor(out=out, in0=th, scalar=1.0, in1=ps, op0=OP.add, op1=OP.mult).then_inc(s.cv_dve, 1)
~~~

The same question has a second side in dt.run, which stands between gate(2) and convolution 0 on PE and before gate_scale(2) on DVE. Does any wait there, in the changed file, make PE wait for DVE after gate_scale(2)?

~~~text
$ cat -n src/zamba/dt.py | sed -n '12,66p'
12	def softplus(k):
13	    t, s = k.t, k.s
14	    k.dve.wait_ge(s.dt_pe, 3)
15	    k.dve.wait_ge(s.norm_act, 24)
16	    for b in range(3):
17	        k.dve.scalar_tensor_tensor(out=t.dx[:, b, :], in0=k.bank[4][:, 8 * b:8 * b + 8], scalar=t.rs[:, 6 + b:7 + b], in1=t.heads[:, 0, :], op0=OP.mult, op1=OP.add).then_inc(s.dt_dve, 1)
18	    k.act.wait_ge(s.dt_dve, 3)
19	    k.act.activation(t.dl[:], t.dx[:], AF.Abs).then_inc(s.dt_act, 1)
20	    k.act.wait_ge(s.dt_act, 1)
21	    k.act.activation(t.dl[:], t.dl[:], AF.Exp, scale=-1.0).then_inc(s.dt_act, 1)
22	    k.act.wait_ge(s.dt_act, 2)
23	    k.act.activation(t.dl[:], t.dl[:], AF.Ln, bias=1.0).then_inc(s.dt_act, 1)
24	    k.dve.wait_ge(s.dt_act, 3)
25	    k.dve.scalar_tensor_tensor(out=t.dt[:], in0=t.dx[:], scalar=0.0, in1=t.dl[:], op0=OP.max, op1=OP.add).then_inc(s.dt_dve, 1)
26	    k.dve.wait_ge(s.dt_dve, 4)
27	    k.dve.wait_ge(s.zc_act, 1)
28	    k.dve.scalar_tensor_tensor(out=t.da[:], in0=t.dt[:], scalar=-1.0, in1=t.ea[:].unsqueeze(1).to_broadcast([128, 3, 8]), op0=OP.mult, op1=OP.mult).then_inc(s.dt_dve, 1)
29	    for i, (out, one, other) in enumerate(((t.dp[:, :, 0], t.da, None), (t.dr[:], t.da, t.dp[:, :, 0]), (t.dp[:, :, 1], t.dr, None), (t.dp[:, :, 2], t.dr, t.dp[:, :, 1]))):
30	        k.dve.wait_ge(s.dt_dve, 5 + i)
31	        ins = k.dve.tensor_copy(out, one[:]) if other is None else k.dve.tensor_tensor(out=out, in0=one[:], in1=other, op=OP.subtract)
32	        ins.then_inc(s.dt_dve, 1)
33	    k.dve.tensor_scalar(out=t.dh[:], in0=t.dt[:], scalar1=config.HALF, scalar2=None, op0=OP.mult).then_inc(s.dt_dve, 1)
34	def run(k):
35	    t, s, ps = k.t, k.s, k.bank[4]
36	    k.pe.wait_ge(s.dt_dve, 9)
37	    for b in range(3):
38	        pairs = [(t.tri[:] if r == b else t.ones[:], t.dp[:, r, i]) for r in range(b + 1) for i in range(3)]
39	        last = matmul.run(k, ps[:, 32 + 8 * b:40 + 8 * b], pairs)
40	    last.then_inc(s.run_pe, 1)
41	    sums, parts = ps[:, 32:56].rearrange("p (b h) -> p b h", b=3), t.split[:, 0]
42	    k.dve.wait_ge(s.run_pe, 1)
43	    k.dve.wait_ge(s.dt_dve, 10)
44	    k.dve.tensor_copy(parts[:, :, 0:8], sums).then_inc(s.run_dve, 1)
45	    k.dve.wait_ge(s.run_dve, 1)
46	    k.dve.tensor_tensor(out=t.dr[:], in0=sums, in1=parts[:, :, 0:8], op=OP.subtract).then_inc(s.run_dve, 1)
47	    k.dve.wait_ge(s.run_dve, 2)
48	    k.dve.tensor_copy(parts[:, :, 8:16], t.dr[:]).then_inc(s.run_dve, 1)
49	    k.dve.wait_ge(s.run_dve, 3)
50	    k.dve.tensor_tensor(out=parts[:, :, 16:24], in0=t.dr[:], in1=parts[:, :, 8:16], op=OP.subtract).then_inc(s.run_dve, 1)
51	    k.dve.wait_ge(s.run_dve, 4)
52	    k.dve.tensor_scalar(out=t.split[:, 1], in0=parts, scalar1=-1.0, scalar2=None, op0=OP.mult).then_inc(s.run_dve, 1)
53	def turn(k):
54	    t, s, half = k.t, k.s, k.bank[4][:].bitcast(BF16)
55	    k.pe.wait_ge(s.run_dve, 5)
56	    for i in range(2):
57	        for b in range(3):
58	            last = k.pe.transpose(half[0:24, i * 384 + b * 128:i * 384 + (b + 1) * 128], t.split[:, i, b, :], t.ident[:])
59	    last.then_inc(s.run_tp, 1)
60	    k.act.wait_ge(s.run_tp, 1)
61	    k.act.wait_ge(s.zc_dve, 26)
62	    for i, to in enumerate((t.run, t.nrun)):
63	        k.act.copy(to[0:24, :], half[0:24, i * 384:(i + 1) * 384]).then_inc(s.run_act, 1)
~~~

Neither file shows another PE wait ahead of convolution 1 that needs DVE past gate_scale(2): conv.py lines 5 and 6 need zu_dve 6 and ss_dve 6, and dt.py line 36 needs dt_dve 9, all counts from DVE work before that read. With zs_dve 2 for both early convolutions, does the race detector report PE writing bank 7 while DVE still has to read it?

In src/zamba/conv.py line 8, zs_dve 2 + i makes convolution 1 wait for zs_dve 3, the increment of gate_scale(2) after DVE has read gate(2) from bank 7. The change moved gate(2) ahead of the convolutions, so this wait guards that bank. With count 2 for both, zu_dve 6, ss_dve 6 and dt_dve 9 are all met by earlier DVE work, and DVE reaches gate_scale(2) only after the chain of dt.run. PE may then overwrite bank 7 before the read, an unordered write and read.

~~~diff
--- a/src/zamba/conv.py
+++ b/src/zamba/conv.py
@@ -5,7 +5,7 @@
     k.pe.wait_ge(s.zu_dve, 6)
     k.pe.wait_ge(s.ss_dve, 6)
     if i < 2:
-        k.pe.wait_ge(s.zs_dve, 2 + i)
+        k.pe.wait_ge(s.zs_dve, 2)
     if i < 2:
         q = slice(64 * i, 64 * i + 64)
         ps = k.bank[6 + i][0:64, 0:384]
~~~

Data race: the race detector should stop the run with a RaceCondition on bank 7, between the PE matmul of convolution 1 at conv.py line 17 and the DVE read in gate_scale(2) of project.py.

~~~text
tile_stack_glmedge_zamba_falcon3.py: 46 modules, 1637 lines
E   concourse.bass_interp.WorkerRaceCondition: Worker process crashed during simulation: 1 (exit code 1), 2 (exit code 1), 3 (exit code 1), 4 (exit code 1), 5 (exit code 1), 6 (exit code 1), 7 (exit code 1), 8 (exit code 1)
E   Worker 1 raised bass_rust.PsumBankConflict: PSUM bank conflict (core 0): DVE READ(psum) and the earlier PE WRITE(psum) both use PSUM bank 7, partitions 0-31, and nothing orders them: the earlier instruction is PE instruction #1931 and engine DVE is only synchronized with PE instructions through #1923. Two engines may not access one 2048-byte PSUM bank within the same 32-partition quadrant at the same time, reads included and whether or not their bytes overlap (here partitions 0-63 on PE and 0-127 on DVE): the bank is one single-ported RAM per partition and the hardware does not arbitrate. On trn2 the NEFF runs to completion and NRT reports TRAINIUM_NC_ERROR_TYPE_PSUM_COLLISION (NRT_EXEC_COMPLETED_WITH_ERR, code 1004), a colliding read can return corrupted data and a colliding Activation or DVE write is mostly dropped; measured for every pairing of a PE write, an Activation read or write and a DVE read or write in one block, clean across quadrants and across banks. Order the two with a semaphore wait, or put them on different banks. (neuron-cc's scheduler fences such pairs, in a p
E   Prior Instruction I-2958 :  PE Matmult out=[dt.float32@psum_set+3584:[[4096, 64], [1, 384]]] in=[dt.bfloat16@timed_kernel/u_155_set+125716:[[1940, 64], [1, 384]], dt.bfloat16@timed_kernel/diag_150_set+166336:[[2560, 64], [1, 64]]] start_tensor_calc=False stop_tensor_calc=True tile_size=(64, 64) tile_position=(64, 0)  update:S[cv_pe]++1 layer=timed_kernel
E   Current Instruction I-2938 : DVE TensorTensor wait:S[x2_dve]>=9 out=[dt.bfloat16@timed_kernel/zs_151_set+1024:[[1536, 128], [1, 512]]] in=[dt.float32@psum_set+3584:[[4096, 128], [1, 512]], dt.float32@timed_kernel/bc_117_set+256:[[768, 128], [0, 4], [1, 128]]] op=AluOpType.mult  update:S[zs_dve]++1 layer=timed_kernel
E   Prior WRITE AP: PhysicalAccessPattern(ap=[[4096, 64], [1, 384]], offset=3584, dtype=dt.float32, dynamic_ap_info=None, memref='psum', memsetref='psum_set', shape_register=None, bass_ap=None)
E   Current READ AP: PhysicalAccessPattern(ap=[[4096, 128], [1, 512]], offset=3584, dtype=dt.float32, dynamic_ap_info=None, memref='psum', memsetref='psum_set', shape_register=None, bass_ap=None)
E   Prior Instruction Traceback:
E     File "test_sim_stack_glmedge_zamba_falcon3.py", line 1161, in test_tile_stack_glmedge_zamba_falcon3
E       _rtest()
E     File "test_sim_stack_glmedge_zamba_falcon3.py", line 867, in test_tile_stack_glmedge_zamba_falcon3
E       _ret = tile_stack_glmedge_zamba_falcon3_kernel(tc, ins, outs)
E     File "src/main.py:16, in tile_stack_glmedge_zamba_falcon3_kernel
E       schedule__run(tc, ins, outs)
E     File "src/schedule.py:152, in schedule__run
E       schedule__zamba_front(k)
E     File "src/schedule.py:77, in schedule__zamba_front
E       zamba_conv__convolve(k, i)
E     File "src/zamba/conv.py:17, in zamba_conv__convolve
E       last = k.pe.matmul(ps, lhsT, rhs, start=j == 0, stop=j == 3)
E   Current Instruction Traceback:
E     File "test_sim_stack_glmedge_zamba_falcon3.py", line 1161, in test_tile_stack_glmedge_zamba_falcon3
E       _rtest()
E     File "test_sim_stack_glmedge_zamba_falcon3.py", line 867, in test_tile_stack_glmedge_zamba_falcon3
E       _ret = tile_stack_glmedge_zamba_falcon3_kernel(tc, ins, outs)
E     File "src/main.py:16, in tile_stack_glmedge_zamba_falcon3_kernel
E       schedule__run(tc, ins, outs)
E     File "src/schedule.py:152, in schedule__run
E       schedule__zamba_front(k)
E     File "src/schedule.py:75, in schedule__zamba_front
E       zamba_project__gate_scale(k, 2)
E     File "src/zamba/project.py:61, in zamba_project__gate_scale
E       k.dve.tensor_tensor(out=zamba_project___four(t.zs[:, b, :]), in0=zamba_project___four(k.bank[zamba_project__GATE[b]]), in1=t.bc[:, b, :].unsqueeze(1).to_broadcast([128, 4, 128]), op=common_types__OP.mult).then_inc(s.zs_dve, 1)
E   (The other workers' errors are in this exception's `raised`, and on stderr.)
1 failed
~~~

## Why

The change moves gate(2), which fills bank 7, ahead of the convolutions, and convolution 1 writes that bank. In src/zamba/conv.py its PE wait becomes zs_dve 3, the increment of gate_scale(2), by which DVE reads bank 7. With this wait the kernel passed; with only that count lowered to 2, the run failed on bank 7, with nothing ordering the PE matmul at conv.py line 17 and DVE's read in gate_scale(2). The runs do not isolate the bank 4 accumulation, the later key turns or the guard of bank 1.

The try named the right pair but forecast RaceCondition; worker 1's message names PsumBankConflict.

Convolution 1 held where its zs_dve count covered the last gate_scale scheduled before it, 2 before the change and 3 after, and failed where 2 remained with gate_scale(2) ahead.

Read before the verdict: src/zamba/link.py:1-30, src/zamba/scan.py:1-50, src/common/exchange.py:1-75, src/schedule.py:22-100, src/common/arena.py:1-45, src/glmedge/down.py:14-55.
